# Will this change to a Trainium2 kernel pass its check?

The kernel runs 3 model parts in a row (loftr, citri, dsdec) on the 8 cores of one Trainium2 chip. It is written with Tile and Bass and kept as a source tree under src/, which a build step joins into one file. The check builds it, runs it in the instruction-level simulator with the race detector on, and compares the outputs with a reference. The source before the change passes.

## The change

~~~diff
--- a/src/citri/down.py
+++ b/src/citri/down.py
@@ -3,7 +3,7 @@
 from src.citri.plan import WDOWN
 from src.common import stream
 from src.common.gemm import block, product
-from src.common.ops import AF, OP, spread
+from src.common.ops import AF, OP
 W, BANK = 14, 5
 def begin(k, n):
     a = k.a
@@ -43,15 +43,6 @@
         nc.scalar.wait_ge(k.pe, n.pe + i + 1)
         nc.scalar.activation(out=a.psend[:, o, :], in_=out, func=AF.Identity, bias=a.vc2[:, at:at + 1]).then_inc(k.act, 1)
     return n._replace(pe=n.pe + len(blocks), act=n.act + len(blocks))
-def rest(k, n):
-    pool, a = k.nc.gpsimd, k.a
-    pool.wait_ge(k.dve, n.dve)
-    pool.wait_ge(k.pair.parts, HALF)
-    pool.tensor_tensor(a.yT[:], a.precv[:], spread(a.gl[:, 2, :], 2, 128), OP.mult).then_inc(k.pool, 1)
-    pool.wait_ge(k.pool, n.pool + 1)
-    z = a.yT[:].rearrange("p (h b) t -> p h b t", h=2)
-    pool.tensor_tensor(z, z, spread(a.y0o[:], 1, 2), OP.add).then_inc(k.pool, 1)
-    return n._replace(pool=n.pool + 2)
 def own(k, n, blocks):
     for o in blocks:
         ins = product(k, k.a.f32(6 + o // 4)[:, o % 4 * 128:o % 4 * 128 + 128], ((block(k.a.wdown, i, o), k.a.hid2[:, i, 0, 0:128]) for i in range(8)))
@@ -59,11 +50,20 @@
             ins.then_inc(k.pe, 1)
             n = n._replace(pe=n.pe + 1)
     return n
-def gated(k, n, pe, pool):
+def scaled(k, n, pe):
+    for o in range(8):
+        k.nc.scalar.wait_ge(k.pe, pe - 1 + o // 4)
+        k.nc.scalar.mul(k.a.yT[:, o, :], k.a.f32(6 + o // 4)[:, o % 4 * 128:o % 4 * 128 + 128], k.a.gl[:, 2, o:o + 1]).then_inc(k.act, 1)
+    return n._replace(act=n.act + 8)
+def gated(k, n, act):
     nc, a = k.nc, k.a
-    nc.vector.wait_ge(k.pool, pool)
+    nc.vector.wait_ge(k.pair.parts, HALF)
     for o in range(8):
-        nc.vector.wait_ge(k.pe, pe - 1 + o // 4)
-        nc.vector.scalar_tensor_tensor(a.y1T[:, o, :], a.f32(6 + o // 4)[:, o % 4 * 128:o % 4 * 128 + 128], a.gl[:, 2, o:o + 1], a.yT[:, o, :], OP.mult, OP.add).then_inc(k.dve, 1)
-    return n._replace(dve=n.dve + 8)
+        nc.vector.scalar_tensor_tensor(a.y1T[:, o, :], a.precv[:, o, :], a.gl[:, 2, o:o + 1], a.y0o[:, o % 4, :], OP.mult, OP.add).then_inc(k.dve, 1)
+    nc.vector.wait_ge(k.act, act)
+    for h in range(2):
+        s = slice(4 * h, 4 * h + 4)
+        nc.vector.wait_ge(k.dve, n.dve + 4 * h + 4)
+        nc.vector.tensor_tensor(a.y1T[:, s, :], a.y1T[:, s, :], a.yT[:, s, :], OP.add).then_inc(k.dve, 1)
+    return n._replace(dve=n.dve + 10)
 
--- a/src/citri/out.py
+++ b/src/citri/out.py
@@ -1,7 +1,7 @@
 def turn(k, n, dve, mark):
     nc, a = k.nc, k.a
     for b in range(8):
-        nc.tensor.wait_ge(k.dve, dve - 7 + b)
+        nc.tensor.wait_ge(k.dve, dve - 1 + b // 4)
         ins = nc.tensor.transpose(a.bf(6)[:, b * 128:b * 128 + 128], a.y1T[:, b, :], a.ident[:])
     ins.then_inc(k.pe, 1)
     nc.scalar.wait_ge(k.pe, n.pe + 1)
--- a/src/citri/plan.py
+++ b/src/citri/plan.py
@@ -1,8 +1,8 @@
-WUP, WDOWN, WSQ, WEX = 4, 6, 7, 8
+WUP, WDOWN, WSQ, WEX = 11, 13, 14, 15
 DENSE = (
-    "ones10 vc2 diag wup wdown wsq wex vr3 vc3 csb cs turn ub mu2 c2 c2q rs3 gb2 hid2 pat wq3 qs qpad whose "
+    "ones10 vc2 diag wup wdown wsq wex vr3 vc3 csb cs turn ub mu2 c2 c2q rs3 gb2 hid2 pat wq3 rot lat2 lat3 lat4 lat5 latT2 qs qpad whose "
 )
 PAIR = (
-    "ident brow pat y0o gb2 h3p psend vc2 wup wdown wsq ysb wgate wupg wuk wukT wkv lat0 lat1 lat2 lat3 lat4 lat5 rot latT0 latT1 "
+    "ident brow pat y0o gb2 h3p psend vc2 wdown wsq ysb wuk wukT wkv lat3 lat4 lat5 latT3 latT4 latT5 "
 )
 
--- a/src/common/arena.py
+++ b/src/common/arena.py
@@ -47,18 +47,18 @@
 ]
 W1 = [("wk", [128, 4, 512], BF), ("wv", [128, 4, 512], BF), ("wq", [128, 4, 512], BF), ("wo", [128, 4, 512], BF)]
 W1B = [("wdown", [128, 8, 1024], BF)]
+W1C = [("wupg", [128, 16, 384], BF)]
 W2 = [("wmup", [128, 4, 1024], BF), ("wmdown", [128, 8, 512], BF)]
 W2B = [("wgate", [128, 16, 384], BF), ("hidall", [128, 8, 144], BF), ("fall", [128, 8, 96], BF)]
 W3 = [("wup", [128, 8, 1024], BF)]
 W3B = [(f"wuv{b}", [128, 2048], BF) for b in range(4)]
-W4 = [("wupg", [128, 16, 384], BF)]
+W4 = [(f"latT{b}", [128, 4, 512], BF) for b in range(3)]
 DIAG = [("diag", [128, 8, 11, 128], BF)]
-DIAGB = [(f"latT{b}", [128, 4, 512], BF) for b in range(6)]
-OWN = [("wq3", [128, 16, 384], BF), ("wsq", [128, 8, 128], BF), ("wex", [128, 1024], BF), *((f"lat{b}", [128, 4, 512], BF) for b in range(6)),
+DIAGB = [("wq3", [128, 16, 384], BF), ("wo3", [128, 16, 256], BF)]
+DIAGC = [("wdown3", [128, 24, 256], BF)]
+OWN = [*((f"latT{b}", [128, 4, 512], BF) for b in range(3, 6)), ("wsq", [128, 8, 128], BF), ("wex", [128, 1024], BF), *((f"lat{b}", [128, 4, 512], BF) for b in range(6)),
        ("rot", [128, 6, 4, 64], BF),
        ("wkv", [128, 16, 72], BF), ("wuk", [128, 4, 2, 128], BF), ("wukT", [128, 2, 512], BF)]
-LATE = [("wdown3", [128, 24, 256], BF)]
-LATE2 = [("wo3", [128, 16, 256], BF)]
 def plan():
     spots, marks = {}, {}
     def put(mark, base, items, room=None):
@@ -75,15 +75,16 @@
     put("act3b", c, ACT3B, 12832)
     e = put("w1", d, W1)
     put("w1b", d, W1B, e - d)
+    put("w1c", d, W1C, e - d)
     f = put("w2", e, W2)
     put("w2b", e, W2B, f - e)
     h = put("w3", f, W3)
     put("w3b", f, W3B, h - f)
     f = put("w4", h, W4)
-    g = max(put("diag", f, DIAG), put("diagb", f, DIAGB))
+    g = put("diag", f, DIAG)
+    put("diagb", f, DIAGB, g - f)
+    put("diagc", f, DIAGC, 12288)
     put("own", g, OWN)
-    put("late", g, LATE, 12288)
-    put("late2", spots["rot"][0], LATE2, 9472)
     return spots, marks
 class Arena:
     def __init__(self, nc):
--- a/src/common/exchange.py
+++ b/src/common/exchange.py
@@ -1,7 +1,9 @@
 from src.common.cores import CHIP_ARMS, engines, target
 EVERY = [list(range(8))]
-def broadcast(tc, *moves):
+def broadcast(tc, *moves, before=None):
     with tc.collective(replica_groups=EVERY, shared_outs=[dst for dst, _, _ in moves], sems=len(moves)) as cc:
+        if before:
+            before()
         incs = [cc.remote_dma_broadcast_einops(dst, src, remote_sem=recv, **pattern) for (dst, src, pattern), recv in zip(moves, cc.sems)]
         for (dst, _, _), recv, inc in zip(moves, cc.sems, incs):
             cc.wait_inc(recv, inc, acquire=[dst])
--- a/src/dsdec/cache.py
+++ b/src/dsdec/cache.py
@@ -13,7 +13,7 @@
         for h in range(2):
             k.nc.tensor.wait_ge(*((k.dve, dve) if h else (k.act, act)))
             if h == 0:
-                stream.wait(k.nc.tensor, k, LAT + first + i)
+                stream.wait(k.nc.tensor, k, LAT[first + i])
             cols = [slice(128 * (2 * h + c), 128 * (2 * h + c) + 128) for c in range(2)]
             transposes.turn(k, pair[h], ((k.a.lat[first + i][:, j, cols[c]], c * 512 + j * 128) for c in range(2) for j in range(4))).then_inc(k.pe, 1)
     return n._replace(pe=n.pe + 2 * len(banks))
--- a/src/dsdec/load.py
+++ b/src/dsdec/load.py
@@ -4,18 +4,17 @@
     return tile[:, :, 0:352], k.ins["dsdec_w_" + name].rearrange("(b p) c -> p b c", p=128), ()
 def values(k, b):
     return k.a.wuv[b][:], k.ins["dsdec_w_uv"].rearrange("(b p) h e -> p b (h e)", p=128)[:, b], ()
-def second(k):
-    a, ins = k.a, k.ins
-    return [(a.wq3[:], ins["dsdec_w_q"].rearrange("(b p) c -> p b c", p=128), ()), (a.wuk[:], ins["dsdec_w_uk"].rearrange("(b p) h e -> p b h e", p=128), ()),
-            *(cache(k, b) for b in range(2))]
-def rest(k):
-    return [*(cache(k, b) for b in range(2, 6)), (k.a.rot[:], k.ins["dsdec_rot_past"].rearrange("b (p j) c -> p b j c", p=128), ())]
+def keys(k):
+    return k.a.wuk[:], k.ins["dsdec_w_uk"].rearrange("(b p) h e -> p b h e", p=128), ()
+def second(k, conv):
+    return [(k.a.wq3[:], k.ins["dsdec_w_q"].rearrange("(b p) c -> p b c", p=128), ((k.pe, conv),)),
+            (k.a.rot[:], k.ins["dsdec_rot_past"].rearrange("b (p j) c -> p b j c", p=128), ())]
 def latent(k):
     k.nc.sync.dma_start(out=k.a.wkv[:], in_=k.ins["dsdec_w_kv"].rearrange("(b p) c -> p b c", p=128)).then_inc(k.small.latent, 16)
 def third(k):
-    return [columns_of(k, k.a.wgate, "gate"), columns_of(k, k.a.wupg, "up")]
+    return [*(values(k, b) for b in range(4)), columns_of(k, k.a.wgate, "gate")]
 def fourth(k):
-    return [*(values(k, b) for b in range(4)), (k.a.wo3[:], k.ins["dsdec_w_o"].rearrange("(b p) c -> p b c", p=128), ())]
+    return [(k.a.wo3[:], k.ins["dsdec_w_o"].rearrange("(b p) c -> p b c", p=128), ()), columns_of(k, k.a.wupg, "up")]
 def sixth(k):
     w = k.ins["dsdec_w_down"].rearrange("(r i) c -> i r c", r=8)
     t = k.a.wdown3[:].rearrange("p (r o) c -> p r o c", o=3)
--- a/src/dsdec/plan.py
+++ b/src/dsdec/plan.py
@@ -1,11 +1,10 @@
-WQ, WUK, LAT, ROT, WGATE, WUP, WUV, WO, WDOWN = 9, 10, 11, 17, 18, 19, 20, 24, 25
+LAT, WUK, WQ, ROT, WUV, WGATE, WO, WUP, WDOWN = (1, 2, 3, 5, 6, 7), 8, 16, 17, 18, 22, 23, 24, 25
 GATE = (
-    "ident eps e2r sq sqb vc2 gl wex x3f x3 x3q xg vc3 r3 r3c ones10 wq3 wkv qn qr turn wukT rot rotT lat2 lat3 lat4 lat5 latT2 latT3 latT4 latT5 wgate wupg "
-    "wdown hid2 precv yT y0o y1T "
+    "ident eps e2r sq sqb vc2 gl wex x3f x3 x3q xg vc3 r3 r3c ones10 wq3 wkv qn qr turn wukT rot rotT wuv0 wuv1 wuv2 wuv3 wgate wdown hid2 precv yT y0o y1T "
 )
 ATTEND = (
     "ones5 ident eps qall qpad kvall latn lsq gc krt turn latT0 latT1 latT2 latT3 latT4 latT5 rotT newT P smx dg PT whose pn PTn lat0 lat1 lat2 lat3 lat4 lat5 ctxT wuv0 wuv1 wuv2 "
-    "wuv3 wo3 fall "
+    "wuv3 wo3 wupg fall "
 )
 PROJECT = (
     "ones5 wo3 mixall "
--- a/src/dsdec/query.py
+++ b/src/dsdec/query.py
@@ -57,7 +57,7 @@
     nc.vector.wait_ge(k.pe, n.pe + 2)
     nc.vector.tensor_copy(qs[0:64, 8:10], a.f32(0)[0:64, 0:96].rearrange("p (i s b) -> p i s b", i=2, s=8)).then_inc(mark, 1)
     return n._replace(pe=n.pe + 2)
-def scatter(k):
+def scatter(k, before):
     exchange.broadcast(k.tc, (k.a.kvall[:], k.a.kvs[:], dict(rearrange="R (S b) c -> S b R c")),
-                       (k.a.qall[:].rearrange("p r i b -> p r (i b)"), k.a.qs[:].rearrange("p s i b -> p (s i b)"), dict(rearrange="R p (S f) -> S p R f")))
+                       (k.a.qall[:].rearrange("p r i b -> p r (i b)"), k.a.qs[:].rearrange("p s i b -> p (s i b)"), dict(rearrange="R p (S f) -> S p R f")), before=before)
 
--- a/src/dsdec/vectors.py
+++ b/src/dsdec/vectors.py
@@ -35,8 +35,7 @@
         for i in range(3):
             k.nc.vector.memset(a.whose[32 * i:32 * i + 32, t, 3 * t + i:3 * t + i + 1], 1.0).then_inc(k.dve, 1)
     return n._replace(dve=n.dve + 7, pool=n.pool + 2)
-def pads(k, n):
-    for t in (k.a.wgate, k.a.wupg):
-        k.nc.gpsimd.memset(t[:, :, 352:384], 0.0).then_inc(k.pool, 1)
-    return n._replace(pool=n.pool + 2)
+def pad(k, n, w):
+    k.nc.gpsimd.memset(w[:, :, 352:384], 0.0).then_inc(k.pool, 1)
+    return n._replace(pool=n.pool + 1)
 
--- a/src/loftr/load.py
+++ b/src/loftr/load.py
@@ -1,6 +1,7 @@
 import concourse.bass as bass
 from src.citri import load as citri
 from src.common import consts, stream
+from src.dsdec import load as cache
 from src.dsdec import vectors as dsdec
 from src.loftr.plan import WQ
 def weights(k, *names):
@@ -28,7 +29,7 @@
     bias(sp, k.small.loftr, 3, "b_o")
     consts.rows(sp, k.small.loftr, a.vr1b, [ins["loftr_" + v] for v in ("g_m", "b_m", "b_mup", "b_mdown")])
     sp.wait_ge(k.small.values, 32)
-    stream.run(k, WQ, weights(k, "w_q", "w_o"))
+    stream.run(k, WQ, [*weights(k, "w_q"), *(cache.cache(k, b) for b in range(2))])
     citri.vectors(k)
     dsdec.vectors(k)
 def columns(k, n):
--- a/src/loftr/plan.py
+++ b/src/loftr/plan.py
@@ -1,7 +1,7 @@
-WQ, WO, WMUP, WMDOWN = range(4)
+WQ, WO, WMUP, WMDOWN = 0, 4, 9, 10
 STATE = (
-    "ident ones5 ones10 ones11 e0 eps edge x vr1 vr1b brow vc1 xh st1 mv1 rs1 hT neg ek kk vv qT sn sd wk wv wq wo vr2 vr2b vc2 gl vr3 "
-    "gc csb "
+    "ident ones5 ones10 ones11 e0 eps edge x vr1 vr1b brow vc1 xh st1 mv1 rs1 hT neg ek kk vv qT sn sd wk wv wq vr2 vr2b vc2 gl vr3 "
+    "gc csb lat0 lat1 latT0 latT1 "
 )
 DENSE = (
     "ident e0 eps edge sall sn sd qT neg mixT x brow wo x1b ones5 mu1 c1 c1q rs2 h2 gb1 vc1 wmup hid1 wmdown y0c y0o "
--- a/src/schedule.py
+++ b/src/schedule.py
@@ -28,6 +28,7 @@
         n = kv.activate(k, n, p.pe)
         n = kv.state(k, n, k.mark.state)
         n = query.project(k, n)
+        n = cache.latents(k, n, 0, ((2, 3, 0), (6, 7, 0)))
         n = load2.taps(k, n)
         n = load2.columns(k, n)
         n = load.columns(k, n)
@@ -38,13 +39,17 @@
     return n
 def second(k, n):
     a = k.a
-    with section(k, "dense", "0123", plan1.DENSE + plan2.DENSE, ("h3", 1, "h3 wuk lat0 lat1", "4567"), ("y0r", 3, "y0r")):
+    with section(k, "dense", "0123", plan1.DENSE + plan2.DENSE, ("h3", 1, "h3 wuk", "4567"), ("y0r", 3, "y0r")):
         stream.behind(k, 1)
         n = vectors.columns(k, n)
         n = mlp.bias(k, n)
         n = norm2.bias(k, n)
         n = conv.diagonals(k, n, range(8))
         n = down.begin(k, n)
+        stream.run(k, plan3.LAT[2], [load3.cache(k, 2)])
+        stream.run(k, plan1.WO, load.weights(k, "w_o"))
+        stream.run(k, plan3.LAT[3], [*(load3.cache(k, b) for b in range(3, 6)), load3.keys(k)])
+        n = cache.latents(k, n, 2, ((1, 6, 0),))
         n = state.total(k, n)
         n = query.mix(k, n)
         n = o = oproj.run(k, n)
@@ -62,18 +67,17 @@
         k.nc.vector.wait_ge(k.dve, n.dve)
         k.nc.vector.nop().then_inc(k.mark.h3, 1)
         n = u = up.run(k, n, True)
-        stream.run(k, plan3.WQ, load3.second(k))
+        stream.run(k, plan3.WQ, load3.second(k, c))
         close(k, n, "dense")
     k.tc.no_sync_barrier()
     return n, [u.act - 3 + b for b in range(4)]
 def half(k, n, free):
-    with section(k, "pair", "0123", plan2.PAIR, ("gate", 3, "e2s hid2", "4567")):
+    with section(k, "pair", "0123", plan2.PAIR, ("gate", 3, "e2s hid2 wup wgate", "4567")):
         stream.behind(k, 2)
         load3.latent(k)
-        stream.run(k, plan3.LAT + 2, load3.rest(k))
-        n = vectors.pads(k, n)
+        n = vectors.pad(k, n, k.a.wgate)
         n = cache.keys(k, n, 4)
-        n = cache.latents(k, n, 0, ((6, 7, 0), (6, 7, 1)))
+        n = cache.latents(k, n, 3, ((6, 7, 0), (5, 4, 0), (6, 7, 1)))
         before = n.act
         n = up.run(k, n, False, free, down.rows(k, n, before))
         n = n._replace(pe=n.pe + 1)
@@ -88,32 +92,28 @@
     a = k.a
     with section(k, "gate", "01234567", plan3.GATE, ("kvs", 1, "kvs"), ("qs", 2, "qs"), ("y1r", 1, "y1r")):
         stream.behind(k, 3)
-        stream.run(k, plan3.WGATE, load3.third(k))
+        stream.run(k, plan3.WUV, load3.third(k))
         n = down.own(k, n, range(6))
         n = gate.excite(k, n)
-        pool = down.rest(k, n).pool
         n = w = down.own(k, n, range(6, 8))
         n = gate.forward(k, n)
         n = f = query3.norm(k, n)
-        n = q = query3.project(k, n, f, k.mark.kvs)
+        n = h = down.scaled(k, n, w.pe)
+        n = query3.project(k, n, f, k.mark.kvs)
         n = query3.absorb(k, n, k.mark.qs)
         k.nc.tensor.wait_ge(k.mark.qs, 2)
-        n = g = down.gated(k, n._replace(pool=pool), w.pe, pool)
-        n = r = cache.rotary(k, n, (1, 2, 3))
-        n = s = cache.latents(k, n, 2, ((4, 5, 0),))
-        spots = ((0, 1, 0, r.dve - 1), (2, 3, r.act, r.dve))
-        before = n.pe
-        n = cache.copied(k, cache.turned(k, n, 3, spots), 3, spots, before)
-        n = cache.latents(k, n, 5, ((4, 5, 0),))
+        n = g = down.gated(k, n, h.act)
+        n = cache.rotary(k, n, (1, 2, 3))
         n = out2.turn(k, n, g.dve, k.mark.y1r)
         close(k, n, "gate")
     return n
 def fourth(k, n):
     with section(k, "attend", "0123456", plan3.ATTEND, ("mixs", 1, "mixs")):
         stream.behind(k, 4)
-        stream.run(k, plan3.WUV, load3.fourth(k))
+        stream.run(k, plan3.WO, load3.fourth(k))
         n = p = scores.pack(k, n)
         n = final.blank(k, n)
+        n = vectors.pad(k, n, k.a.wupg)
         k.nc.tensor.wait_ge(k.act, p.act)
         k.nc.tensor.wait_ge(k.dve, p.dve)
         n = u = scores.past(k, n, 0, range(5))
@@ -153,8 +153,9 @@
     gate.gather(k)
     stream.release(k)
     pair.parts(k, n)
-    n = third(k, n)
-    query3.scatter(k)
+    got = []
+    query3.scatter(k, lambda: got.append(third(k, n)))
+    (n,) = got
     stream.release(k)
     with solo(k, "rows1", k.y1[:, :], a.y1r[:]):
         rows.send(k, out2.places(k, k.y1), k.far.y1, k.sent.y1)
~~~

## Review

The diff moves latT0 to latT2 into W4, wupg into the W1 span, and wq3, wo3 and wdown3 onto the DIAG span in src/common/arena.py. Which bytes do the moved tiles now share, and with which older tiles?

~~~text
$ cat -n src/common/arena.py | sed -n '1,80p'
1	from src.common.ops import BF, F32
2	BASE, END = 16640, 229344
3	BANKS = 8
4	def lay(base, *items):
5	    out = {}
6	    for name, shape, dtype in items:
7	        size = 4 if dtype == F32 else 2
8	        for n in shape[1:]:
9	            size *= n
10	        out[name] = (base, shape, dtype)
11	        base += -(-size // 32) * 32
12	    return out, base
13	CONST = [
14	    ("ident", [128, 128], BF), ("ones5", [128, 128], BF), ("ones10", [128, 128], BF), ("ones11", [128, 128], BF),
15	    ("e0", [128, 182], BF), ("edge", [128, 4], F32), ("eps", [128, 4], F32), ("brow", [128, 4, 512], BF),
16	    ("vr1", [8, 128], BF), ("vr1b", [20, 128], BF), ("vc1", [128, 28], F32), ("vr2", [88, 128], BF), ("vr2b", [57, 128], BF), ("vc2", [128, 145], F32),
17	    ("vr3", [32, 128], BF), ("vc3", [128, 32], F32), ("turn", [64, 64], BF), ("gc", [6, 512], BF),
18	    ("whose", [96, 2, 6], BF), ("cs", [64, 2], F32), ("csb", [64, 2], BF),
19	]
20	ACT1 = [
21	    ("x", [128, 2, 512], BF), ("xh", [128, 2, 512], BF), ("st1", [128, 2, 6], F32), ("mv1", [128, 2, 2], F32), ("rs1", [128, 2], F32),
22	    ("hT", [128, 4, 182], BF), ("neg", [128, 2, 512], F32), ("ek", [128, 2, 512], BF), ("kk", [128, 2, 512], BF), ("vv", [128, 2, 4, 129], BF),
23	    ("ssend", [128, 4, 65], BF), ("sall", [128, 8, 260], BF), ("sn", [128, 4, 128], BF), ("sd", [128, 4, 128], BF),
24	    ("qT", [128, 4, 182], BF), ("mixT", [128, 4, 182], BF), ("x1b", [128, 4, 182], BF), ("c1", [128, 4, 182], BF), ("c1q", [128, 4, 182], BF),
25	    ("mu1", [128, 182], F32), ("rs2", [128, 182], F32), ("h2", [128, 4, 183], BF), ("gb1", [128, 8], F32), ("hid1", [128, 8, 182], BF),
26	]
27	KEEP = [("y0c", [128, 4, 182], BF), ("y0o", [128, 4, 128], BF), ("y0r", [128, 2, 512], BF)]
28	ACT2 = [
29	    ("ub", [128, 8, 128], BF), ("c2", [128, 8, 128], BF), ("c2q", [128, 8, 128], BF), ("mu2", [128, 128], F32), ("rs3", [128, 128], F32),
30	    ("h3", [128, 8, 129], BF), ("gb2", [128, 8], F32), ("h3p", [128, 8, 129], BF),
31	    ("hid2", [128, 8, 2, 132], BF), ("pat", [128, 14], BF), ("precv", [128, 8, 128], BF), ("yT", [128, 8, 128], BF), ("ysb", [128, 8], BF),
32	    ("e2s", [128, 121], BF), ("e2r", [128, 8, 121], BF), ("sq", [128, 4], F32), ("sqb", [128, 1], BF), ("gl", [128, 3, 8], F32),
33	    ("y1T", [128, 8, 128], BF), ("y1r", [128, 1024], BF),
34	]
35	ACT3 = [
36	    ("x3f", [128, 8, 48], F32), ("x3", [128, 8, 48], BF), ("x3q", [128, 8, 48], BF), ("xg", [128, 16, 48], BF), ("r3", [128, 48], F32), ("r3c", [48, 1], F32),
37	    ("qn", [128, 2, 48], BF), ("qr", [64, 2, 48], BF), ("qs", [128, 8, 10, 6], BF), ("qall", [128, 8, 10, 6], BF), ("qpad", [128, 5, 6, 32], BF),
38	    ("kvs", [48, 72], BF), ("kvall", [6, 8, 72], BF), ("latn", [6, 576], BF), ("lsq", [6, 4], F32), ("krt", [64, 6], BF),
39	    ("newT", [128, 5, 6], BF), ("P", [96, 2, 512], BF), ("smx", [96, 2, 8], F32), ("dg", [96, 2, 96], BF), ("PT", [128, 2, 4, 96], BF), ("pn", [96, 2, 6], BF), ("PTn", [6, 2, 96], BF), ("ctxT", [128, 4, 96], BF),
40	    ("y2T", [128, 16, 48], BF), *((f"y2r{q}", [48, 512], BF) for q in range(4)), ("rotT", [64, 6, 512], BF),
41	]
42	PSEND = [("psend", [128, 8, 128], BF)]
43	ACT3B = [
44	    ("mixs", [128, 16, 6], BF), ("mixall", [128, 8, 96], BF), ("os", [128, 2, 48], BF), ("oall", [128, 8, 96], BF),
45	    ("xn", [128, 16, 48], F32), ("xnq", [128, 16, 48], BF), ("xg2", [128, 16, 48], BF), ("r4", [128, 48], F32),
46	    ("gt", [128, 3, 48], F32), ("tt", [128, 3, 48], F32), ("ut", [128, 3, 48], F32), ("hid3", [128, 3, 48], BF), ("fs", [128, 96], BF),
47	]
48	W1 = [("wk", [128, 4, 512], BF), ("wv", [128, 4, 512], BF), ("wq", [128, 4, 512], BF), ("wo", [128, 4, 512], BF)]
49	W1B = [("wdown", [128, 8, 1024], BF)]
50	W2 = [("wmup", [128, 4, 1024], BF), ("wmdown", [128, 8, 512], BF)]
51	W2B = [("wgate", [128, 16, 384], BF), ("hidall", [128, 8, 144], BF), ("fall", [128, 8, 96], BF)]
52	W3 = [("wup", [128, 8, 1024], BF)]
53	W3B = [(f"wuv{b}", [128, 2048], BF) for b in range(4)]
54	W4 = [("wupg", [128, 16, 384], BF)]
55	DIAG = [("diag", [128, 8, 11, 128], BF)]
56	DIAGB = [(f"latT{b}", [128, 4, 512], BF) for b in range(6)]
57	OWN = [("wq3", [128, 16, 384], BF), ("wsq", [128, 8, 128], BF), ("wex", [128, 1024], BF), *((f"lat{b}", [128, 4, 512], BF) for b in range(6)),
58	       ("rot", [128, 6, 4, 64], BF),
59	       ("wkv", [128, 16, 72], BF), ("wuk", [128, 4, 2, 128], BF), ("wukT", [128, 2, 512], BF)]
60	LATE = [("wdown3", [128, 24, 256], BF)]
61	LATE2 = [("wo3", [128, 16, 256], BF)]
62	def plan():
63	    spots, marks = {}, {}
64	    def put(mark, base, items, room=None):
65	        got, end = lay(base, *items)
66	        assert room is None or end <= base + room, (mark, end - base, room)
67	        spots.update(got)
68	        marks[mark] = end
69	        return end
70	    a = put("const", BASE, CONST)
71	    b = max(put("act1", a, ACT1), put("act3", a, ACT3))
72	    c = put("keep", b, KEEP)
73	    d = put("act2", c, ACT2)
74	    put("psend", spots["c2"][0], PSEND, 2048)
75	    put("act3b", c, ACT3B, 12832)
76	    e = put("w1", d, W1)
77	    put("w1b", d, W1B, e - d)
78	    f = put("w2", e, W2)
79	    put("w2b", e, W2B, f - e)
80	    h = put("w3", f, W3)
~~~

Lines 48-61 show sizes, taking 2 bytes each: wq3 12288 plus wo3 8192 fit in diag 22528, and wupg 12288 lies on wk, wv, wq and the head of wdown. Hazards: wq3 load against diag reads, wupg against wdown, moved latents against banks, nested third, stream numbers. In what order does src/schedule.py issue them?

~~~text
$ cat -n src/schedule.py | sed -n '12,91p'
12	from src.dsdec import mlp as mlp3
13	from src.dsdec import oproj as oproj3
14	from src.dsdec import plan as plan3
15	from src.dsdec import query as query3
16	from src.loftr import kv, load, mlp, norm, oproj, out, query, state
17	from src.loftr import plan as plan1
18	def first(k):
19	    with section(k, "state", "01234567", plan1.STATE, ("state", 4, "ssend")):
20	        load.start(k)
21	        n = consts.fixed(k, START)
22	        k.nc.tensor.wait_ge(k.dve, 1)
23	        consts.warm(k, 3, 60)
24	        n, ready = norm.run(k, n)
25	        n = p = kv.project(k, n, ready)
26	        consts.warm(k, 5, 12)
27	        n = kv.counts(k, n)
28	        n = kv.activate(k, n, p.pe)
29	        n = kv.state(k, n, k.mark.state)
30	        n = query.project(k, n)
31	        n = load2.taps(k, n)
32	        n = load2.columns(k, n)
33	        n = load.columns(k, n)
34	        n = consts.means(k, n)
35	        n = state.blank(k, n)
36	        consts.warm(k, 3, 24)
37	        close(k, n, "state")
38	    return n
39	def second(k, n):
40	    a = k.a
41	    with section(k, "dense", "0123", plan1.DENSE + plan2.DENSE, ("h3", 1, "h3 wuk lat0 lat1", "4567"), ("y0r", 3, "y0r")):
42	        stream.behind(k, 1)
43	        n = vectors.columns(k, n)
44	        n = mlp.bias(k, n)
45	        n = norm2.bias(k, n)
46	        n = conv.diagonals(k, n, range(8))
47	        n = down.begin(k, n)
48	        n = state.total(k, n)
49	        n = query.mix(k, n)
50	        n = o = oproj.run(k, n)
51	        n = mlp.norm(k, n)
52	        n = mlp.up(k, n)
53	        n = vectors.turn(k, n)
54	        n = mlp.down(k, n)
55	        stream.run(k, plan1.WMUP, load.weights(k, "w_mup", "w_mdown"))
56	        stream.run(k, plan2.WUP, load2.second(k, o.pe))
57	        n, ready = conv.edges(k, n)
58	        n = conv.run(k, n, ready, lambda n: out.copy(k, out.turn(k, n), n.pe + 1, k.mark.y0r))
59	        c = n.pe
60	        n = vectors.blank(k, n)
61	        n = norm2.run(k, n, c)
62	        k.nc.vector.wait_ge(k.dve, n.dve)
63	        k.nc.vector.nop().then_inc(k.mark.h3, 1)
64	        n = u = up.run(k, n, True)
65	        stream.run(k, plan3.WQ, load3.second(k))
66	        close(k, n, "dense")
67	    k.tc.no_sync_barrier()
68	    return n, [u.act - 3 + b for b in range(4)]
69	def half(k, n, free):
70	    with section(k, "pair", "0123", plan2.PAIR, ("gate", 3, "e2s hid2", "4567")):
71	        stream.behind(k, 2)
72	        load3.latent(k)
73	        stream.run(k, plan3.LAT + 2, load3.rest(k))
74	        n = vectors.pads(k, n)
75	        n = cache.keys(k, n, 4)
76	        n = cache.latents(k, n, 0, ((6, 7, 0), (6, 7, 1)))
77	        before = n.act
78	        n = up.run(k, n, False, free, down.rows(k, n, before))
79	        n = n._replace(pe=n.pe + 1)
80	        n = gate.sums(k, n, k.mark.gate)
81	        m, act = n, n.act
82	        n = down.partial(k, n, range(1), act)
83	        n = gate.squeeze(k, n, k.mark.gate)
84	        n = down.partial(k, n, range(1, 8), act)
85	        close(k, n, "pair")
86	    return n
87	def third(k, n):
88	    a = k.a
89	    with section(k, "gate", "01234567", plan3.GATE, ("kvs", 1, "kvs"), ("qs", 2, "qs"), ("y1r", 1, "y1r")):
90	        stream.behind(k, 3)
91	        stream.run(k, plan3.WGATE, load3.third(k))
~~~

Lines 55-65 show WMUP, WUP and WQ runs late in dense, with c = n.pe taken after conv.run. The change puts LAT and WO runs ahead of these. How does src/common/stream.py, imported in the diff, count runs, waits, behind and release, and on which engine?

~~~text
$ cat -n src/common/stream.py | sed -n '1,70p'
1	from src.common.kernel import RING
2	def run(k, first, loads):
3	    sp = k.nc.sync
4	    for i, (out, src, credits) in enumerate(loads, first):
5	        if i >= RING:
6	            sp.wait_ge(k.ring[i % RING], 16 * (i // RING))
7	        for sem, value in credits:
8	            sp.wait_ge(sem, value)
9	        sp.dma_start(out=out, in_=src).then_inc(k.ring[i % RING], 16)
10	def landed(k, i):
11	    return k.ring[i % RING], 16 * (i // RING + 1)
12	def wait(engine, k, i):
13	    engine.wait_ge(*landed(k, i))
14	def release(k):
15	    k.tc.no_sync_barrier()
16	    k.nc.gpsimd.nop().then_inc(k.go, 1)
17	    k.tc.no_sync_barrier()
18	def behind(k, i):
19	    k.nc.sync.wait_ge(k.go, i)
~~~

The same diff lines name section, close and the stream calls in src/schedule.py. Which lines of src/ define section and call stream.run, stream.wait, stream.behind and stream.release, and which definitions decide the tile and bank ownership?

~~~text
$ grep -rnE 'def (section|close|solo|run|latents|turned|copied|rotary|keys|broadcast|diagonals|fixed|warm|product|taps|begin|columns|total)\(|stream\.(run|wait|behind|release|wait_all)|LAT\b|WUK\b|WUV\b' src
src/citri/down.py:8:def begin(k, n):
src/citri/down.py:25:            stream.wait(nc.tensor, k, WDOWN)
src/citri/norm.py:4:def run(k, n, pe):
src/citri/gate.py:20:    stream.wait(nc.tensor, k, WSQ)
src/citri/gate.py:38:    stream.wait(nc.tensor, k, WEX)
src/citri/conv.py:5:def diagonals(k, n, blocks):
src/citri/conv.py:24:def run(k, n, ready, half):
src/citri/up.py:7:def run(k, n, own, free=(), between=None):
src/citri/load.py:10:def taps(k, n):
src/citri/load.py:14:def columns(k, n):
src/schedule.py:42:        stream.behind(k, 1)
src/schedule.py:55:        stream.run(k, plan1.WMUP, load.weights(k, "w_mup", "w_mdown"))
src/schedule.py:56:        stream.run(k, plan2.WUP, load2.second(k, o.pe))
src/schedule.py:65:        stream.run(k, plan3.WQ, load3.second(k))
src/schedule.py:71:        stream.behind(k, 2)
src/schedule.py:73:        stream.run(k, plan3.LAT + 2, load3.rest(k))
src/schedule.py:90:        stream.behind(k, 3)
src/schedule.py:91:        stream.run(k, plan3.WGATE, load3.third(k))
src/schedule.py:113:        stream.behind(k, 4)
src/schedule.py:114:        stream.run(k, plan3.WUV, load3.fourth(k))
src/schedule.py:140:def run(k):
src/schedule.py:144:    stream.release(k)
src/schedule.py:151:    stream.release(k)
src/schedule.py:154:    stream.release(k)
src/schedule.py:158:    stream.release(k)
src/schedule.py:178:    stream.release(k)
src/schedule.py:180:        stream.behind(k, 5)
src/schedule.py:181:        stream.run(k, plan3.WDOWN, load3.sixth(k))
src/common/sections.py:2:def section(k, name, banks, names, *ready):
src/common/sections.py:5:def solo(k, mark, *tensors):
src/common/sections.py:7:def close(k, n, name):
src/common/gemm.py:1:def product(k, out, pieces, start=True, stop=True, shared=False):
src/common/stream.py:2:def run(k, first, loads):
src/common/consts.py:7:def fixed(k, n):
src/common/consts.py:22:def warm(k, bank, count):
src/common/exchange.py:3:def broadcast(tc, *moves):
src/loftr/norm.py:40:def run(k, n):
src/loftr/query.py:8:    stream.wait(nc.tensor, k, WQ)
src/loftr/mlp.py:30:    stream.wait(nc.tensor, k, WMUP)
src/loftr/mlp.py:44:    stream.wait(nc.tensor, k, WMDOWN)
(64 lines in all)
~~~

stream.py lines 2-9 issue loads on the sync engine, index i waiting for the earlier holder of its ring place. Line 36 of src/schedule.py warms bank 3 after the new latents call on banks 2, 3, 6 and 7. In src/dsdec/cache.py, who writes and drains those banks, behind which waits?

~~~text
$ cat -n src/dsdec/cache.py | sed -n '1,60p'
1	from src.common import stream
2	from src.dsdec.plan import LAT, ROT, WUK
3	from src.common import transposes
4	def keys(k, n, bank):
5	    nc, a = k.nc, k.a
6	    stream.wait(nc.tensor, k, WUK)
7	    transposes.turn(k, bank, ((a.wuk[:, c, h, :], h * 512 + c * 128) for h in range(2) for c in range(4))).then_inc(k.pe, 1)
8	    nc.vector.wait_ge(k.pe, n.pe + 1)
9	    nc.vector.tensor_copy(a.wukT[:].rearrange("p h c -> p (h c)"), a.bf(bank)).then_inc(k.dve, 1)
10	    return n._replace(pe=n.pe + 1, dve=n.dve + 1)
11	def turned(k, n, first, banks):
12	    for i, (*pair, act, dve) in enumerate(banks):
13	        for h in range(2):
14	            k.nc.tensor.wait_ge(*((k.dve, dve) if h else (k.act, act)))
15	            if h == 0:
16	                stream.wait(k.nc.tensor, k, LAT + first + i)
17	            cols = [slice(128 * (2 * h + c), 128 * (2 * h + c) + 128) for c in range(2)]
18	            transposes.turn(k, pair[h], ((k.a.lat[first + i][:, j, cols[c]], c * 512 + j * 128) for c in range(2) for j in range(4))).then_inc(k.pe, 1)
19	    return n._replace(pe=n.pe + 2 * len(banks))
20	def copied(k, n, first, banks, pe):
21	    nc = k.nc
22	    for i, (*pair, _, _) in enumerate(banks):
23	        for h, (engine, copy, sem) in enumerate(((nc.scalar, nc.scalar.copy, k.act), (nc.vector, nc.vector.tensor_copy, k.dve))):
24	            engine.wait_ge(k.pe, pe + 2 * i + h + 1)
25	            copy(k.a.latT[first + i][:, 2 * h:2 * h + 2, :].rearrange("p c s -> p (c s)"), k.a.bf(pair[h])).then_inc(sem, 1)
26	    return n._replace(act=n.act + len(banks), dve=n.dve + len(banks))
27	def latents(k, n, first, banks):
28	    banks = [(x, y, n.act + left, n.dve + left) for x, y, left in banks]
29	    return copied(k, turned(k, n, first, banks), first, banks, n.pe)
30	def rotary(k, n, banks):
31	    nc, a = k.nc, k.a
32	    stream.wait(nc.tensor, k, ROT)
33	    for i in range(3):
34	        bank = a.bf(banks[i])
35	        transposes.turn(k, banks[i], ((a.rot[:, 2 * i + b, j, :], b * 512 + j * 128) for b in range(2) for j in range(4))).then_inc(k.pe, 1)
36	        engine, copy, sem = ((nc.scalar, nc.scalar.copy, k.act) if i == 1 else (nc.vector, nc.vector.tensor_copy, k.dve))
37	        engine.wait_ge(k.pe, n.pe + i + 1)
38	        copy(a.rotT[:, 2 * i:2 * i + 2, :].rearrange("p b s -> p (b s)"), bank[0:64, :]).then_inc(sem, 1)
39	    return n._replace(pe=n.pe + 3, act=n.act + 1, dve=n.dve + 2)
~~~

The earlier result shows consts.warm is called at schedule.py lines 23, 26 and 36 with banks 3, 5 and 3. Which engine does src/common/consts.py make write that bank, and does it wait for a drain of bank 3 before it?

~~~text
$ cat -n src/common/consts.py | sed -n '1,60p'
1	import math
2	import concourse.bass as bass
3	import numpy as np
4	from src.common import transposes
5	from src.common.ops import AF, OP
6	from src.loftr.config import EPS, EPS_MIX, ROWS, SMALL
7	def fixed(k, n):
8	    nc, a = k.nc, k.a
9	    for t, v in ((a.ones5[:], 1 / 512), (a.brow[:], 0.0), (a.e0[:], 0.0)):
10	        nc.vector.memset(t, v).then_inc(k.dve, 1)
11	    nc.vector.wait_ge(k.dve, n.dve + 3)
12	    for t, v in ((a.e0[0:1, :], 1.0), *((a.eps[:, i:i + 1], v) for i, v in enumerate((EPS, EPS_MIX, EPS_MIX * SMALL, math.log(SMALL))))):
13	        nc.vector.memset(t, v).then_inc(k.dve, 1)
14	    nc.gpsimd.memset(a.ident[:], 0.0).then_inc(k.pool, 1)
15	    nc.gpsimd.wait_ge(k.pool, n.pool + 1)
16	    nc.gpsimd.affine_select(out=a.ident[:], in_=a.ident[:], compare_op=OP.not_equal, fill=1.0, base=0, pattern=[[-1, 128]], channel_multiplier=1).then_inc(k.pool, 1)
17	    return n._replace(dve=n.dve + 8, pool=n.pool + 2)
18	def means(k, n):
19	    for t, v in ((k.a.ones10[:], 1 / 1024), (k.a.ones11[:], 1 / 2048)):
20	        k.nc.vector.memset(t, v).then_inc(k.dve, 1)
21	    return n._replace(dve=n.dve + 2)
22	def warm(k, bank, count):
23	    for i in range(count):
24	        k.nc.tensor.matmul(k.a.f32(bank)[:, 0:128], k.a.ones5[:], k.a.ones5[:], start=True, stop=True)
25	def edges(k, engine, pid):
26	    table = np.ones((8, 128, 4), np.float32)
27	    own = np.zeros(256, np.float32)
28	    for first, count, before, after in ROWS:
29	        own[first + before:first + count - after] = 1
30	    table[:, :, 0], table[:, :, 1] = own[:128], own[128:]
31	    table[0, :, 2] = 0
32	    table[7, :, 3] = 0
33	    masks = k.nc.inline_tensor(table, name="masks")
34	    engine.dma_start(out=k.a.edge[:], in_=masks[bass.ds(pid, 1), :, :].rearrange("o p f -> (o p) f")).then_inc(k.small.edge, 16)
35	def rows(engine, sem, tile, vectors):
36	    at = 0
37	    for v in vectors:
38	        flat = v.rearrange("(r c) -> r c", c=128) if len(v.shape) == 1 else v.rearrange("j (b c) -> (j b) c", c=128)
39	        engine.dma_start(out=tile[at:at + flat.shape[0], :], in_=flat).then_inc(sem, 16)
40	        at += flat.shape[0]
41	def turn(k, n, rows, count, bank, out):
42	    nc, a = k.nc, k.a
43	    transposes.turn(k, bank, ((rows[0:count, :], 0),)).then_inc(k.pe, 1)
44	    nc.scalar.wait_ge(k.pe, n.pe + 1)
45	    nc.scalar.activation(out=out, in_=a.bf(bank)[:, 0:count], func=AF.Copy).then_inc(k.act, 1)
46	    return n._replace(pe=n.pe + 1, act=n.act + 1)
~~~

The taps and columns calls at schedule.py lines 31-32 stand between the new latents call and the warm call. Which banks do they use in src/citri/load.py, and does the tensor engine wait there for a count that covers the latents copies?

~~~text
$ cat -n src/citri/load.py | sed -n '1,45p'
1	from src.common import consts
2	def second(k, o):
3	    a, ins = k.a, k.ins
4	    up, down = (ins[f"citri_w_{v}0"].rearrange("(b p) c -> p b c", p=128) for v in ("up", "down"))
5	    return [*((a.wup[:, 4 * i:4 * i + 4, :], up[:, 4 * i:4 * i + 4, :], ()) for i in range(2)), (a.wdown[:], down, ((k.pe, o),)),
6	            (a.wsq[:], ins["citri_w_sq0"].rearrange("(b p) c -> p b c", p=128), ()), (a.wex[:], ins["citri_w_ex0"][:, :], ())]
7	def vectors(k):
8	    consts.rows(k.nc.sync, k.small.taps, k.a.vr2, [k.ins["citri_taps0"]])
9	    consts.rows(k.nc.sync, k.small.citri, k.a.vr2b, [k.ins["citri_" + v] for v in ("g_a0", "b_a0", "b_up0", "b_down0", "b_sq0", "b_ex0", "ls0")])
10	def taps(k, n):
11	    k.nc.tensor.wait_ge(k.small.taps, 16)
12	    k.nc.tensor.wait_ge(k.act, n.act)
13	    return consts.turn(k, n, k.a.vr2, 88, 7, k.a.vc2[:, 0:88])
14	def columns(k, n):
15	    k.nc.tensor.wait_ge(k.small.citri, 112)
16	    n = consts.turn(k, n, k.a.vr2b, 49, 2, k.a.vc2[:, 88:137])
17	    k.nc.scalar.wait_ge(k.act, n.act)
18	    k.nc.scalar.mul(k.a.gl[:, 0, :], k.a.vc2[:, 129:137], 0.5).then_inc(k.act, 1)
19	    return n._replace(act=n.act + 1)
~~~

src/citri/load.py lines 11-13 wait for k.small.taps and k.act, not for k.dve, then turn into bank 7, which src/dsdec/cache.py lines 23-25 have the vector engine drain; the consts.py warm lines hold no wait. Do the src/ definitions of transposes.turn, bf and f32, and the RING value, add an order or a separate bank address?

~~~text
$ grep -rnE 'tensor\.transpose\(|def (bf|f32|turn)\(|RING =|banks?\[|psum|return self\.bank|tensor\.wait_ge\(k\.dve|\.view|BANKS' src
src/citri/norm.py:13:    nc.tensor.wait_ge(k.dve, n.dve)
src/citri/gate.py:21:    nc.tensor.wait_ge(k.dve, n.dve)
src/citri/conv.py:4:BANKS = (0, 1, 7)
src/citri/conv.py:29:        out = a.f32(BANKS[s // 3])[:, (s % 3) * CONV_N:(s % 3 + 1) * CONV_N]
src/citri/conv.py:39:    bank = a.f32(BANKS[i])[:, 0:m * CONV_N].rearrange("p (b c) -> p b c", b=m)
src/citri/conv.py:41:        out.append((bank[:, :, first:first + n], slice(3 * i, 3 * i + m), slice(at, at + n), m))
src/citri/out.py:1:def turn(k, n, dve, mark):
src/citri/out.py:4:        nc.tensor.wait_ge(k.dve, dve - 7 + b)
src/citri/out.py:5:        ins = nc.tensor.transpose(a.bf(6)[:, b * 128:b * 128 + 128], a.y1T[:, b, :], a.ident[:])
src/schedule.py:22:        k.nc.tensor.wait_ge(k.dve, 1)
src/schedule.py:118:        k.nc.tensor.wait_ge(k.dve, p.dve)
src/common/arena.py:3:BANKS = 8
src/common/arena.py:97:        self.bank = [nc.alloc_psum_tensor(f"bank{i}", [128, 512], F32) for i in range(BANKS)]
src/common/arena.py:99:        return [getattr(self, n)[:] for n in names.split()] + [self.bank[int(b)][:] for b in banks]
src/common/arena.py:100:    def f32(self, i):
src/common/arena.py:101:        return self.bank[i][:]
src/common/arena.py:102:    def bf(self, i):
src/common/arena.py:103:        return self.bank[i][:].bitcast(BF)
src/common/consts.py:41:def turn(k, n, rows, count, bank, out):
src/common/transposes.py:1:def turn(k, bank, pieces):
src/common/transposes.py:4:        ins = k.nc.tensor.transpose(k.a.bf(bank)[0:m, at:at + n], src, k.a.ident[0:n, 0:n])
src/common/kernel.py:7:RING = 8
src/loftr/norm.py:21:    nc.tensor.wait_ge(k.dve, n.dve + 1)
src/loftr/query.py:32:                nc.tensor.wait_ge(k.dve, n.dve - 1 + i)
src/loftr/kv.py:9:            out = a.f32(banks[t])[:m, :]
src/loftr/kv.py:38:    nc.tensor.wait_ge(k.dve, n.dve)
src/loftr/mlp.py:16:    nc.tensor.wait_ge(k.dve, n.dve)
src/loftr/out.py:5:def turn(k, n):
src/loftr/oproj.py:16:        nc.tensor.wait_ge(k.dve, n.dve - 1 + h)
src/dsdec/latent.py:12:    nc.tensor.transpose(a.bf(0)[0:64, 24:30], kv[:, 512:576], a.ident[0:6, 0:6])
src/dsdec/latent.py:13:    nc.tensor.wait_ge(k.dve, n.dve + 1)
src/dsdec/latent.py:15:        ins = nc.tensor.transpose(a.bf(0)[:, c * 6:c * 6 + 6], a.latn[:, c * 128:c * 128 + 128], a.ident[0:6, 0:6])
src/dsdec/latent.py:23:    nc.tensor.wait_ge(k.dve, n.dve - 1)
src/dsdec/query.py:46:    nc.tensor.wait_ge(k.dve, n.dve - 1)
src/dsdec/query.py:52:    nc.tensor.wait_ge(k.dve, n.dve)
src/dsdec/final.py:20:        nc.tensor.wait_ge(k.dve, n.dve + q + 2)
src/dsdec/vectors.py:13:def turn(k, n):
src/dsdec/weights.py:13:def turn(k, n, t, dve):
src/dsdec/weights.py:16:    nc.tensor.wait_ge(k.dve, dve)
src/dsdec/weights.py:18:        nc.tensor.matmul(bank[:, j * 96:j * 96 + 96], a.P[:, t, j * 128:j * 128 + 128], a.dg[:, t, :], start=True, stop=True)
(53 lines in all)
~~~

The stream grep listed section at line 2 and close at line 7 of src/common/sections.py. The diff puts third, with its section, inside the collective of broadcast. What do section and close build, and could the nesting or the tile lists order or refuse the bank 7 accesses?

~~~text
$ cat -n src/common/sections.py | sed -n '1,30p'
1	CLOSERS = 4
2	def section(k, name, banks, names, *ready):
3	    done = {(getattr(k.fin, name), CLOSERS): k.a.pick(names, banks)} | {(getattr(k.mark, m), value): k.a.pick(*what) for m, value, *what in ready}
4	    return k.tc.tile_critical(name=name, done=done)
5	def solo(k, mark, *tensors):
6	    return k.tc.tile_critical(name=mark, done={(getattr(k.mark, mark), 1): list(tensors)})
7	def close(k, n, name):
8	    for engine, sem, count in ((k.nc.tensor, k.pe, n.pe), (k.nc.scalar, k.act, n.act), (k.nc.vector, k.dve, n.dve), (k.nc.gpsimd, k.pool, n.pool)):
9	        engine.wait_ge(sem, count)
10	        engine.nop().then_inc(getattr(k.fin, name), 1)
~~~

sections.py lines 2-10 make a section a tile_critical whose engines close on counts; transposes.py and arena.py lines 100-103 show one shared bank, no wait. Does lib/concourse say whether a tile_critical may stand inside an open collective, as the new third does?

~~~text
$ grep -rnE 'def (collective|tile_critical|__enter__|__exit__|remote_dma_broadcast_einops|wait_inc|no_sync_barrier)\b|class .*(Collective|Critical)|nested|inside a (collective|critical)|cannot be nested' lib/concourse
(library or docs, not printed)
~~~

The stream grep placed src/schedule.py's run at line 140 and its releases at lines 144 to 178, which the nested third now stands among. In what order do the sections, the releases and the collectives follow, and does a release that a nested engine waits for still come before it?

~~~text
$ cat -n src/schedule.py | sed -n '108,187p'
108	        n = out2.turn(k, n, g.dve, k.mark.y1r)
109	        close(k, n, "gate")
110	    return n
111	def fourth(k, n):
112	    with section(k, "attend", "0123456", plan3.ATTEND, ("mixs", 1, "mixs")):
113	        stream.behind(k, 4)
114	        stream.run(k, plan3.WUV, load3.fourth(k))
115	        n = p = scores.pack(k, n)
116	        n = final.blank(k, n)
117	        k.nc.tensor.wait_ge(k.act, p.act)
118	        k.nc.tensor.wait_ge(k.dve, p.dve)
119	        n = u = scores.past(k, n, 0, range(5))
120	        n = latent.norm(k, n)
121	        n = scores.past(k, n, 1, range(2))
122	        n = latent.rotary(k, n)
123	        n = m = weights.maximum(k, n, 0, u.pe)
124	        n = v = scores.past(k, n, 1, range(2, 5))
125	        n = w = scores.new(k, n._replace(dve=m.dve - 2))._replace(dve=m.dve)
126	        n = e = weights.powers(k, n, 0, m.dve)
127	        n = q = weights.late(k, n, 0, w.pe, m.dve)
128	        n = x = weights.maximum(k, n, 1, v.pe)
129	        n = f = weights.factors(k, n, 0, q.act)
130	        n = weights.powers(k, n, 1, x.dve)
131	        n = z = weights.late(k, n, 1, w.pe, x.dve)
132	        n = weights.turn(k, n, 0, f.dve)
133	        n = g = weights.factors(k, n, 1, z.act)
134	        n = weights.turn(k, n, 1, g.dve)
135	        n = context.context(k, n)
136	        n = context.mix(k, n, k.mark.mixs)
137	        consts.warm(k, 3, 24)
138	        close(k, n, "attend")
139	    return n
140	def run(k):
141	    a = k.a
142	    n = first(k)
143	    state.gather(k)
144	    stream.release(k)
145	    n, free = second(k, n)
146	    with solo(k, "rows0", k.y0[:, :], a.y0r[:]):
147	        rows.send(k, out.places(k, k.y0), k.far.y0, k.sent.y0)
148	        k.nc.gpsimd.nop().then_inc(k.mark.rows0, 1)
149	    k.tc.no_sync_barrier()
150	    pair.norm(k)
151	    stream.release(k)
152	    n = half(k, n, free)
153	    gate.gather(k)
154	    stream.release(k)
155	    pair.parts(k, n)
156	    n = third(k, n)
157	    query3.scatter(k)
158	    stream.release(k)
159	    with solo(k, "rows1", k.y1[:, :], a.y1r[:]):
160	        rows.send(k, out2.places(k, k.y1), k.far.y1, k.sent.y1)
161	        k.nc.gpsimd.nop().then_inc(k.mark.rows1, 1)
162	    k.tc.no_sync_barrier()
163	    with solo(k, "y0", k.y0[:, :], a.y0r[:]):
164	        rows.keep(k, out.places(k, k.y0), k.own.y0)
165	        rows.landed(k, k.y0, k.far.y0, 3, (k.own.y0, 48), k.mark.y0)
166	    rows.store(k, k.y0[:, :], k.outs[0][:, :])
167	    n = fourth(k, n)
168	    with solo(k, "y1", k.y1[:, :], a.y1r[:]):
169	        rows.keep(k, out2.places(k, k.y1), k.own.y1)
170	        rows.landed(k, k.y1, k.far.y1, 2, (k.own.y1, 32), k.mark.y1)
171	    sent = oproj3.gather_mix(k)
172	    rows.store(k, k.y1[0:512, :], k.outs[1][0:512, :], sent)
173	    with section(k, "project", "34", plan3.PROJECT, ("os", 1, "os")):
174	        n = oproj3.oproj(k, n, k.mark.os)
175	        consts.warm(k, 3, 32)
176	        close(k, n, "project")
177	    oproj3.gather_o(k)
178	    stream.release(k)
179	    with section(k, "mlp", "2356", plan3.MLP, ("hid3", 1, "hid3")):
180	        stream.behind(k, 5)
181	        stream.run(k, plan3.WDOWN, load3.sixth(k))
182	        n = mlp3.norm(k, n)
183	        n = mlp3.gate(k, n, k.mark.hid3)
184	        consts.warm(k, 6, 24)
185	        close(k, n, "mlp")
186	    sent = mlp3.gather_hidden(k)
187	    rows.store(k, k.y1[512:1024, :], k.outs[1][512:1024, :], sent)
~~~

The grep of lib/concourse pointed to tile_rust.pyi lines 297-323 and 849 and named a nested flag; schedule.py lines 154-157 put the release before third and scatter. Do the docs pages state whether a critical section may stand inside an open collective, and what the entry waits for?

~~~text
$ grep -rnE 'tc\.collective|collective.*(critical|shared_outs|handshake|entry|inside|ready|body)|critical.*collective|shared_outs' docs
(library or docs, not printed)
~~~

The docs lines tell of opening a collective and its wait outside a section; the reads of bank 1 and 6 in dense and wq3 against diag stay open. Does the check report the unordered bank 7 access?

## Verdict

1. The change moves latents 0 and 1 into first(), between query.project and taps (schedule.py:30-31), with banks (2,3) and (6,7).
2. In cache.py:11-29 the scalar engine drains banks 2 and 6 on k.act, and the vector engine drains banks 3 and 7 on k.dve.
3. taps (load.py:10-13) makes the tensor engine wait for k.small.taps and k.act at n.act, then transpose vr2 into bank 7 (consts.py:43). The n.act wait covers the bank 6 copy. The vector copy of bank 7 waits for the fourth latents transpose (k.pe) and nothing makes taps wait for it. arena.py:100-103 gives one address per bank, and transposes.turn takes no wait by itself in the printed line. Bank 7 fires: a tensor write against a vector read.
4. warm(k, 3, 24) (consts.py:22-24) likewise holds no wait before writing bank 3; load.columns of loftr was not read, so this one is open.
5. Sizes: wupg 12288 fits 16384; wq3 plus wo3 is 20480, within diag's 22528. Closed.
6. Stream numbers: release and behind keep their order, and ring 8 waits name earlier loads. No cycle was seen.
7. Open: third inside the collective, wq3 against diag (credit c, conv.run unread), banks in dense and pair. Step 3 weighs most: likely a data race.

Forecast: data race.

## The check

~~~text
tile_stack_loftr_citri_dsdec.py: 49 modules, 1616 lines
E   concourse.bass_interp.WorkerRaceCondition: Worker process crashed during simulation: 1 (exit code 1), 2 (exit code 1), 3 (exit code 1), 4 (exit code 1), 5 (exit code 1), 6 (exit code 1), 7 (exit code 1), 8 (exit code 1)
E   Worker 1 raised bass_rust.PsumBankConflict: PSUM bank conflict (core 0): PE WRITE(bank3) and the earlier DVE READ(bank3) both use PSUM bank 3, partitions 0-31, and nothing orders them: the earlier instruction is DVE instruction #31 and engine PE is only synchronized with DVE instructions through #30. Two engines may not access one 2048-byte PSUM bank within the same 32-partition quadrant at the same time, reads included and whether or not their bytes overlap (here partitions 0-127 on DVE and 0-127 on PE): the bank is one single-ported RAM per partition and the hardware does not arbitrate. On trn2 the NEFF runs to completion and NRT reports TRAINIUM_NC_ERROR_TYPE_PSUM_COLLISION (NRT_EXEC_COMPLETED_WITH_ERR, code 1004), a colliding read can return corrupted data and a colliding Activation or DVE write is mostly dropped; measured for every pairing of a PE write, an Activation read or write and a DVE read or write in one block, clean across quadrants and across banks. Order the two with a semaphore wait, or put them on different banks. (neuron-cc's scheduler fences such pairs, in a p
E   Prior Instruction I-599 : DVE TensorCopy wait:S[at_pe]>=13 out=[dt.bfloat16@timed_kernel/latT0_222_set+1024:[[2048, 128], [1, 1024]]] in=[dt.bfloat16@bank3_set:[[1024, 128], [1, 1024]]]  update:S[at_dve]++1 layer=timed_kernel
E   Current Instruction I-623 :  PE Matmult out=[dt.float32@bank3_set:[[512, 128], [1, 128]]] in=[dt.bfloat16@timed_kernel/ones5_95_set:[[128, 128], [1, 128]], dt.bfloat16@timed_kernel/ones5_95_set:[[128, 128], [1, 128]]] start_tensor_calc=True stop_tensor_calc=True tile_size=(128, 128) tile_position=(0, 0)  layer=timed_kernel
E   Prior READ AP: PhysicalAccessPattern(ap=[[1024, 128], [1, 1024]], offset=0, dtype=dt.bfloat16, dynamic_ap_info=None, memref='bank3', memsetref='bank3_set', shape_register=None, bass_ap=None)
E   Current WRITE AP: PhysicalAccessPattern(ap=[[512, 128], [1, 128]], offset=0, dtype=dt.float32, dynamic_ap_info=None, memref='bank3', memsetref='bank3_set', shape_register=None, bass_ap=None)
E   Prior Instruction Traceback:
E     File "test_sim_stack_loftr_citri_dsdec.py", line 1161, in test_tile_stack_loftr_citri_dsdec
E       _rtest()
E     File "test_sim_stack_loftr_citri_dsdec.py", line 867, in test_tile_stack_loftr_citri_dsdec
E       _ret = tile_stack_loftr_citri_dsdec_kernel(tc, ins, outs)
E     File "src/main.py:9, in tile_stack_loftr_citri_dsdec_kernel
E       schedule__run(common_kernel__Kernel(tc, ins, outs))
E     File "src/schedule.py:142, in schedule__run
E       n = schedule__first(k)
E     File "src/schedule.py:31, in schedule__first
E       n = dsdec_cache__latents(k, n, 0, ((2, 3, 0), (6, 7, 0)))
E     File "src/dsdec/cache.py:29, in dsdec_cache__latents
E       return dsdec_cache__copied(k, dsdec_cache__turned(k, n, first, banks), first, banks, n.pe)
E     File "src/dsdec/cache.py:25, in dsdec_cache__copied
E       copy(k.a.latT[first + i][:, 2 * h:2 * h + 2, :].rearrange("p c s -> p (c s)"), k.a.bf(pair[h])).then_inc(sem, 1)
E   Current Instruction Traceback:
E     File "test_sim_stack_loftr_citri_dsdec.py", line 1161, in test_tile_stack_loftr_citri_dsdec
E       _rtest()
E     File "test_sim_stack_loftr_citri_dsdec.py", line 867, in test_tile_stack_loftr_citri_dsdec
E       _ret = tile_stack_loftr_citri_dsdec_kernel(tc, ins, outs)
E     File "src/main.py:9, in tile_stack_loftr_citri_dsdec_kernel
E       schedule__run(common_kernel__Kernel(tc, ins, outs))
E     File "src/schedule.py:142, in schedule__run
E       n = schedule__first(k)
E     File "src/schedule.py:37, in schedule__first
E       common_consts__warm(k, 3, 24)
E     File "src/common/consts.py:24, in common_consts__warm
E       k.nc.tensor.matmul(k.a.f32(bank)[:, 0:128], k.a.ones5[:], k.a.ones5[:], start=True, stop=True)
E   (The other workers' errors are in this exception's `raised`, and on stderr.)
1 failed
~~~

## Finding the cause

The check answered yes to a race, and worker 1 named bank 3: the warm matmul of src/schedule.py:37 against the vector copy of src/dsdec/cache.py:25. Do the other workers in check.log name bank 7 or other pairs of instructions?

~~~text
$ grep -rnE 'PSUM bank conflict|(Prior|Current) Instruction I-|Worker [0-9]+ raised|S\[at_dve\]>=' check.log
463:E   Worker 1 raised bass_rust.PsumBankConflict: PSUM bank conflict (core 0): PE WRITE(bank3) and the earlier DVE READ(bank3) both use PSUM bank 3, partitions 0-31, and nothing orders them: the earlier instruction is DVE instruction #31 and engine PE is only synchronized with DVE instructions through #30. Two engine
465:E   Prior Instruction I-599 : DVE TensorCopy wait:S[at_pe]>=13 out=[dt.bfloat16@timed_kernel/latT0_222_set+1024:[[2048, 128], [1, 1024]]] in=[dt.bfloat16@bank3_set:[[1024, 128], [1, 1024]]]  update:S[at_dve]++1 layer=timed_kernel
466:E   Current Instruction I-623 :  PE Matmult out=[dt.float32@bank3_set:[[512, 128], [1, 128]]] in=[dt.bfloat16@timed_kernel/ones5_95_set:[[128, 128], [1, 128]], dt.bfloat16@timed_kernel/ones5_95_set:[[128, 128], [1, 128]]] start_tensor_calc=True stop_tensor_calc=True tile_size=(128, 128) tile_position=(0, 0)  layer=
~~~

Between taps and warm at src/schedule.py:37 stands load.columns. In src/loftr/load.py, which banks does columns turn into, and does the tensor engine wait there on k.dve at all?

~~~text
$ cat -n src/loftr/load.py | sed -n '20,50p'
20	    act.wait_ge(k.dve, 2)
21	    for i, (sem, w, b) in enumerate(((k.small.keys, "w_k", "b_k"), (k.small.values, "w_v", "b_v"))):
22	        act.wait_ge(k.small.issued, i)
23	        ((out, src, _),) = weights(k, w)
24	        act.dma_start(out=out, in_=src).then_inc(sem, 16)
25	        bias(act, sem, i, b)
26	    act.preload_act_table_set("natural_log_exp_and_others")
27	    sp.wait_ge(k.dve, 2)
28	    bias(sp, k.small.loftr, 2, "b_q")
29	    bias(sp, k.small.loftr, 3, "b_o")
30	    consts.rows(sp, k.small.loftr, a.vr1b, [ins["loftr_" + v] for v in ("g_m", "b_m", "b_mup", "b_mdown")])
31	    sp.wait_ge(k.small.values, 32)
32	    stream.run(k, WQ, [*weights(k, "w_q"), *(cache.cache(k, b) for b in range(2))])
33	    citri.vectors(k)
34	    dsdec.vectors(k)
35	def columns(k, n):
36	    k.nc.tensor.wait_ge(k.small.loftr, 96)
37	    return consts.turn(k, n, k.a.vr1b, 20, 6, k.a.vc1[:, 8:28])
~~~

The diff leaves src/loftr/query.py just ahead of the new latents call. Which banks does project drain, on which engines, and do the counts it returns cover these drains for the first latents waits on k.act and k.dve?

~~~text
$ cat -n src/loftr/query.py | sed -n '1,45p'
1	from src.common import stream
2	from src.common.ops import AF, OP
3	from src.loftr.config import NP, SMALL
4	from src.loftr.plan import WQ
5	from src.common.gemm import block, product
6	def project(k, n):
7	    nc, a = k.nc, k.a
8	    stream.wait(nc.tensor, k, WQ)
9	    nc.tensor.wait_ge(k.small.loftr, 96)
10	    for h in range(2):
11	        for b in (2 * h, 2 * h + 1):
12	            out = a.f32(4 + h)[:, (b % 2) * NP:(b % 2) * NP + NP]
13	            ins = product(k, out, [(block(a.brow, 2, b), a.e0[:])] + [(block(a.wq, i, b), a.hT[:, i, :]) for i in range(4)])
14	        ins.then_inc(k.pe, 1)
15	    for h in range(2):
16	        nc.vector.wait_ge(k.pe, n.pe + h + 1)
17	        nc.vector.tensor_scalar(a.neg[:, h, 0:2 * NP], a.f32(4 + h)[:, 0:2 * NP], 0.0, None, OP.min).then_inc(k.dve, 1)
18	    for h in range(2):
19	        ek = a.ek[:, h, 0:2 * NP]
20	        nc.scalar.wait_ge(k.dve, n.dve + h + 1)
21	        nc.scalar.activation(out=ek, in_=a.neg[:, h, 0:2 * NP], func=AF.Exp).then_inc(k.act, 1)
22	        nc.vector.wait_ge(k.act, n.act + h + 1)
23	        out = a.qT[:, 2 * h:2 * h + 2, :].rearrange("p b c -> p (b c)")
24	        nc.vector.scalar_tensor_tensor(out, a.f32(4 + h)[:, 0:2 * NP], 0.0, ek, OP.max, OP.add).then_inc(k.dve, 1)
25	    return n._replace(pe=n.pe + 2, act=n.act + 2, dve=n.dve + 4)
26	def mix(k, n):
27	    nc, a = k.nc, k.a
28	    for h in range(2):
29	        for i, (w, bank) in enumerate(((a.sd, 3), (a.sn, 1))):
30	            if h == 0:
31	                nc.tensor.wait_ge(k.act, n.act - 1 + i)
32	                nc.tensor.wait_ge(k.dve, n.dve - 1 + i)
33	            for g in (2 * h, 2 * h + 1):
34	                ins = nc.tensor.matmul(a.f32(bank + h)[:, (g % 2) * NP:(g % 2) * NP + NP], w[:, g, :], a.qT[:, g, :], start=True, stop=True)
35	            ins.then_inc(k.pe, 1)
36	        den = a.neg[:, h, 0:2 * NP]
37	        nc.scalar.wait_ge(k.pe, n.pe + 2 * h + 1)
38	        nc.scalar.activation(out=den, in_=a.f32(3 + h)[:, 0:2 * NP], func=AF.Ln, scale=SMALL, bias=a.eps[:, 2:3]).then_inc(k.act, 1)
39	        nc.scalar.wait_ge(k.act, n.act + 2 * h + 1)
40	        nc.scalar.activation(out=den, in_=den, func=AF.Exp, scale=-1.0, bias=a.eps[:, 3:4]).then_inc(k.act, 1)
41	        nc.vector.wait_ge(k.pe, n.pe + 2 * h + 2)
42	        nc.vector.wait_ge(k.act, n.act + 2 * h + 2)
43	        nc.vector.tensor_tensor(a.mixT[:, 2 * h:2 * h + 2, :].rearrange("p b c -> p (b c)"), a.f32(1 + h)[:, 0:2 * NP], den, OP.mult).then_inc(k.dve, 1)
44	    return n._replace(pe=n.pe + 4, act=n.act + 4, dve=n.dve + 2)
~~~

The new dense latents call uses banks 1 and 6, followed by state.total and query.mix. Does src/loftr/state.py use bank 1 or bank 6 there, and which tensor waits stand before its first write?

~~~text
$ cat -n src/loftr/state.py | sed -n '1,45p'
1	from src.common import exchange
2	from src.common.ops import AF
3	from src.common.gemm import product
4	def blank(k, n):
5	    k.nc.gpsimd.memset(k.a.sn[:], 0.0).then_inc(k.pool, 1)
6	    k.nc.gpsimd.memset(k.a.sd[:], 0.0).then_inc(k.pool, 1)
7	    return n._replace(pool=n.pool + 2)
8	def gather(k):
9	    exchange.broadcast(k.tc, (k.a.sall[:], k.a.ssend[:].rearrange("p g c -> p (g c)"), exchange.GATHER))
10	def total(k, n):
11	    nc, a = k.nc, k.a
12	    out = a.f32(0)[:, 0:260]
13	    product(k, out, ((a.ident[:], a.sall[:, r, :]) for r in range(8))).then_inc(k.pe, 1)
14	    p = out.rearrange("p (g c) -> p g c", g=4)
15	    nc.scalar.wait_ge(k.pe, n.pe + 1)
16	    nc.vector.wait_ge(k.pe, n.pe + 1)
17	    nc.scalar.activation(out=a.sd[0:64, :, 0:64], in_=p[0:64, :, 64:65].broadcast_to([64, 4, 64]), func=AF.Copy).then_inc(k.act, 1)
18	    nc.vector.tensor_copy(a.sd[64:128, :, 64:128], p[64:128, :, 0:1].broadcast_to([64, 4, 64])).then_inc(k.dve, 1)
19	    nc.scalar.activation(out=a.sn[0:64, :, 0:64], in_=p[0:64, :, 0:64], func=AF.Copy).then_inc(k.act, 1)
20	    nc.vector.tensor_copy(a.sn[64:128, :, 64:128], p[64:128, :, 1:65]).then_inc(k.dve, 1)
21	    return n._replace(pe=n.pe + 1, act=n.act + 2, dve=n.dve + 2)
~~~

loftr columns turns into bank 6 without a k.dve wait, and query.mix waits on both counts after total. The changed pair section drains banks 4 to 7. Which banks does src/citri/up.py write next, behind which waits?

~~~text
$ cat -n src/citri/up.py | sed -n '1,50p'
1	from src.citri.config import ORDER, SUM, VEC
2	from src.citri.pair import HALF
3	from src.citri.plan import WUP
4	from src.common import stream
5	from src.common.gemm import block, product
6	from src.common.ops import AF, OP
7	def run(k, n, own, free=(), between=None):
8	    nc, a = k.nc, k.a
9	    x, j, width = (a.h3, 0, 129) if own else (a.h3p, 1, 128)
10	    if not own:
11	        nc.tensor.wait_ge(k.pair.h3, HALF)
12	    for o in range(8):
13	        out = a.f32(o % 4)
14	        if o >= 4 or not own:
15	            nc.tensor.wait_ge(k.act, n.act + o - 3 if o >= 4 else free[o])
16	        ready = [[(k.dve, n.dve - 7 + i), stream.landed(k, WUP + b // 4)] if own and o == 0 else [] for i, b in enumerate(ORDER)]
17	        product(k, out[:, 0:width], ((block(a.wup, b, o), x[:, i, 0:width], *ready[i]) for i, b in enumerate(ORDER))).then_inc(k.pe, 1)
18	        if own:
19	            at = VEC["b_up"] + o
20	            nc.vector.wait_ge(k.pe, n.pe + o + 1)
21	            nc.vector.tensor_tensor(a.gb2[:, o:o + 1], out[:, 128:129], a.vc2[:, at:at + 1], OP.add).then_inc(k.dve, 1)
22	            nc.scalar.wait_ge(k.dve, n.dve + o + 1)
23	        nc.scalar.wait_ge(k.pe, n.pe + o + 1)
24	        with nc.allow_low_precision(reason="sums of 128 positions as operands of PE"):
25	            nc.scalar.activation(out=a.hid2[:, o, j, 0:128], in_=out[:, 0:128], func=AF.Gelu_apprx_tanh, bias=a.gb2[:, o:o + 1],
26	                                 accum_out=a.hid2[:, o, j, SUM:SUM + 1]).then_inc(k.act, 1)
27	        if between:
28	            between(o)
29	    return n._replace(pe=n.pe + 8, act=n.act + 8, dve=n.dve + (8 if own else 0))
~~~

The changed load gives wq3 the credit of k.pe at conv, the n.pe that src/schedule.py takes after conv.run, and wq3 overwrites diag. In src/citri/conv.py, are the diag reads by the tensor engine inside that count?

~~~text
$ cat -n src/citri/conv.py | sed -n '1,60p'
1	from src.citri.config import CONV_N, FIRST, ORDER, OWN_IN, OWN_OUT, TAPS
2	from src.common.ops import OP, spread
3	from src.common.gemm import product
4	BANKS = (0, 1, 7)
5	def diagonals(k, n, blocks):
6	    for b in blocks:
7	        taps = k.a.vc2[:, 0:88].rearrange("p (j b) -> p j b", b=8)[:, :, b]
8	        k.nc.gpsimd.affine_select(out=k.a.diag[:, b], in_=spread(taps, 2, 128), compare_op=OP.is_equal, fill=0.0, base=0,
9	                                  pattern=[[0, TAPS], [-1, 128]], channel_multiplier=1).then_inc(k.pool, 1)
10	    return n._replace(pool=n.pool + len(blocks))
11	def edges(k, n):
12	    nc, a = k.nc, k.a
13	    early, late = (128, 5, 2), (122, 6, 3)
14	    for engine, sem, h, (first, m, e) in ((nc.gpsimd, k.pool, 0, early), (nc.gpsimd, k.pool, 0, late), (nc.vector, k.dve, 1, early), (nc.gpsimd, k.pool, 1, late)):
15	        cols = a.y0c[:, 2 * h:2 * h + 2, first:first + m]
16	        engine.wait_ge(*((k.act, n.act) if h else (k.dve, n.dve)))
17	        engine.tensor_scalar(cols, cols, a.edge[:, e:e + 1], None, OP.mult).then_inc(sem, 1)
18	    at = 0
19	    for first, m in OWN_IN:
20	        nc.gpsimd.tensor_copy(a.y0o[:, :, at:at + m], a.y0c[:, :, first:first + m]).then_inc(k.pool, 1)
21	        at += m
22	    ready = (((k.pool, n.pool + 2),), ((k.pool, n.pool + 3), (k.dve, n.dve + 1)))
23	    return n._replace(dve=n.dve + 1, pool=n.pool + 5), ready
24	def run(k, n, ready, half):
25	    nc, a = k.nc, k.a
26	    for s, b in enumerate(ORDER):
27	        for sem, value in ready[s // 4] if s % 4 == 0 else ():
28	            nc.tensor.wait_ge(sem, value)
29	        out = a.f32(BANKS[s // 3])[:, (s % 3) * CONV_N:(s % 3 + 1) * CONV_N]
30	        ins = product(k, out, ((a.diag[:, b, j, :], a.y0c[:, b % 4, FIRST + j:FIRST + j + CONV_N]) for j in range(TAPS)))
31	        if s in (2, 5, 7):
32	            ins.then_inc(k.pe, 1)
33	            n = n._replace(pe=n.pe + 1)
34	        if s == 4:
35	            n = half(n)
36	    return n
37	def parts(a, i):
38	    out, at, m = [], 0, (3, 3, 2)[i]
39	    bank = a.f32(BANKS[i])[:, 0:m * CONV_N].rearrange("p (b c) -> p b c", b=m)
40	    for first, n in OWN_OUT:
41	        out.append((bank[:, :, first:first + n], slice(3 * i, 3 * i + m), slice(at, at + n), m))
42	        at += n
43	    return out
~~~

The changed scaled and gated in src/citri/down.py read banks 6 and 7, precv, y0o and yT in new places. Which banks and waits do begin, rows, partial and own show, and does any of them clash with latents in the pair section?

~~~text
$ cat -n src/citri/down.py | sed -n '1,70p'
1	from src.citri.config import NEXT, SUM, VEC
2	from src.citri.pair import HALF
3	from src.citri.plan import WDOWN
4	from src.common import stream
5	from src.common.gemm import block, product
6	from src.common.ops import AF, OP
7	W, BANK = 14, 5
8	def begin(k, n):
9	    a = k.a
10	    k.nc.gpsimd.memset(a.pat[:, 0:6], 1.0).then_inc(k.pool, 1)
11	    k.nc.gpsimd.memset(a.pat[:, 6:7], 128.0).then_inc(k.pool, 1)
12	    k.nc.gpsimd.memset(a.pat[:, 7:14], 0.0).then_inc(k.pool, 1)
13	    k.nc.sync.dma_start(out=a.brow[0:1, 0:2, :].rearrange("o i c -> o (i c)"), in_=k.ins["citri_b_down0"].rearrange("(o c) -> o c", o=1)).then_inc(k.small.bdown, 16)
14	    return n._replace(pool=n.pool + 3)
15	def rows(k, n, act):
16	    nc, a = k.nc, k.a
17	    out = [a.f32(BANK)[:, o * W:o * W + W] for o in range(8)]
18	    def piece(i):
19	        nc.tensor.wait_ge(k.act, act + i + 1)
20	        for o in range(8):
21	            ins = nc.tensor.matmul(out[o], block(a.wdown, i, o), a.hid2[:, i, :, NEXT.start:SUM + 1:2], start=False, stop=i == 7, skip_group_check=True)
22	        return ins
23	    def between(o):
24	        if o == 0:
25	            stream.wait(nc.tensor, k, WDOWN)
26	            nc.tensor.wait_ge(k.small.bdown, 16)
27	            for i in range(8):
28	                nc.tensor.matmul(out[i], a.brow[:, i // 4, i % 4 * 128:i % 4 * 128 + 128], a.pat[:], start=i == 0, stop=False, skip_group_check=True)
29	        elif o > 1:
30	            piece(o - 2)
31	        if o == 7:
32	            piece(6)
33	            piece(7).then_inc(k.pe, 1)
34	    return between
35	def partial(k, n, blocks, act):
36	    nc, a = k.nc, k.a
37	    for i, o in enumerate(blocks):
38	        out = a.f32(o % 4)[:, 0:128]
39	        if o >= 4:
40	            nc.tensor.wait_ge(k.act, act + o - 3)
41	        product(k, out, ((block(a.wdown, i, o), a.hid2[:, i, 1, 0:128]) for i in range(8))).then_inc(k.pe, 1)
42	        at = VEC["b_down"] + o
43	        nc.scalar.wait_ge(k.pe, n.pe + i + 1)
44	        nc.scalar.activation(out=a.psend[:, o, :], in_=out, func=AF.Identity, bias=a.vc2[:, at:at + 1]).then_inc(k.act, 1)
45	    return n._replace(pe=n.pe + len(blocks), act=n.act + len(blocks))
46	def own(k, n, blocks):
47	    for o in blocks:
48	        ins = product(k, k.a.f32(6 + o // 4)[:, o % 4 * 128:o % 4 * 128 + 128], ((block(k.a.wdown, i, o), k.a.hid2[:, i, 0, 0:128]) for i in range(8)))
49	        if o % 4 == 3:
50	            ins.then_inc(k.pe, 1)
51	            n = n._replace(pe=n.pe + 1)
52	    return n
53	def scaled(k, n, pe):
54	    for o in range(8):
55	        k.nc.scalar.wait_ge(k.pe, pe - 1 + o // 4)
56	        k.nc.scalar.mul(k.a.yT[:, o, :], k.a.f32(6 + o // 4)[:, o % 4 * 128:o % 4 * 128 + 128], k.a.gl[:, 2, o:o + 1]).then_inc(k.act, 1)
57	    return n._replace(act=n.act + 8)
58	def gated(k, n, act):
59	    nc, a = k.nc, k.a
60	    nc.vector.wait_ge(k.pair.parts, HALF)
61	    for o in range(8):
62	        nc.vector.scalar_tensor_tensor(a.y1T[:, o, :], a.precv[:, o, :], a.gl[:, 2, o:o + 1], a.y0o[:, o % 4, :], OP.mult, OP.add).then_inc(k.dve, 1)
63	    nc.vector.wait_ge(k.act, act)
64	    for h in range(2):
65	        s = slice(4 * h, 4 * h + 4)
66	        nc.vector.wait_ge(k.dve, n.dve + 4 * h + 4)
67	        nc.vector.tensor_tensor(a.y1T[:, s, :], a.y1T[:, s, :], a.yT[:, s, :], OP.add).then_inc(k.dve, 1)
68	    return n._replace(dve=n.dve + 10)
~~~

conv.py lines 30-33 count the last diag read, so c covers wq3. In the pair section down.py lines 25-28 write bank 5 after a WDOWN wait, and up.py lines 11 and 15 wait for pair.h3 and free[0]. Does src/citri/pair.py, imported there, let pair.h3 order the bank 5 scalar copy?

~~~text
$ cat -n src/citri/pair.py | sed -n '1,50p'
1	from src.common import exchange
2	from src.common.sections import solo
3	HALF = 16
4	def norm(k):
5	    with solo(k, "pair", k.a.h3[:], k.a.h3p[:]):
6	        exchange.to_partner(k, ((k.mark.h3, 1),), k.a.h3p[:], k.a.h3[:], k.pair.h3, k.pair.credit)
7	        k.nc.gpsimd.nop().then_inc(k.mark.pair, 1)
8	    k.tc.no_sync_barrier()
9	def parts(k, n):
10	    with solo(k, "parts", k.a.psend[:], k.a.precv[:]):
11	        exchange.to_partner(k, ((k.pair.credit, HALF), (k.act, n.act)), k.a.precv[:], k.a.psend[:], k.pair.parts)
12	        k.nc.gpsimd.nop().then_inc(k.mark.parts, 1)
13	    k.tc.no_sync_barrier()
~~~

src/citri/pair.py lines 4-7 show pair.h3 raised by the partner exchange after mark.h3; no printed line makes it depend on the bank 5 scalar copy, so that pair stays open. Does a k.dve wait in taps, ahead of warm on the tensor engine, remove the reported conflict, and does the check then report another?

The message names the vector copy of bank 3 into latT0 (src/dsdec/cache.py:25) and the warm matmul into bank 3 (src/common/consts.py:24), both in first(). The new latents call drains banks 2 and 6 on the scalar engine and banks 3 and 7 on the vector engine. After it, taps (src/citri/load.py:11-12) waits for k.small.taps and for k.act at n.act; columns of citri and of loftr wait on small semaphores, and warm waits on nothing. So the tensor engine knows the vector engine through #30 and the copy is #31. The bank 7 copy is likewise unordered with the transpose of taps. The inserted latents call in src/schedule.py set it off, since taps and warm lack a k.dve wait.

~~~diff
--- a/src/citri/load.py
+++ b/src/citri/load.py
@@ -10,6 +10,7 @@
 def taps(k, n):
     k.nc.tensor.wait_ge(k.small.taps, 16)
     k.nc.tensor.wait_ge(k.act, n.act)
+    k.nc.tensor.wait_ge(k.dve, n.dve)
     return consts.turn(k, n, k.a.vr2, 88, 7, k.a.vc2[:, 0:88])
 def columns(k, n):
     k.nc.tensor.wait_ge(k.small.citri, 112)
~~~

The bank 3 conflict goes, and bank 7 is ordered by the same wait, because n.dve counts both vector copies. The check then likely passes; if it fails, the likeliest report is bank 5 in the pair section, where rows writes after a scalar copy without a wait found in the printed lines.

~~~text
tile_stack_loftr_citri_dsdec.py: 49 modules, 1617 lines
E   concourse.bass_interp.WorkerRaceCondition: Worker process crashed during simulation: 5 (exit code 1)
E   Worker 5 raised bass_rust.PsumBankConflict: PSUM bank conflict (core 4): PE WRITE(bank5) and the earlier Activation READ(bank5) both use PSUM bank 5, partitions 0-31, and nothing orders them: the earlier instruction is Activation instruction #75 and engine PE is only synchronized with Activation instructions through #74. Two engines may not access one 2048-byte PSUM bank within the same 32-partition quadrant at the same time, reads included and whether or not their bytes overlap (here partitions 0-127 on Activation and 0-127 on PE): the bank is one single-ported RAM per partition and the hardware does not arbitrate. On trn2 the NEFF runs to completion and NRT reports TRAINIUM_NC_ERROR_TYPE_PSUM_COLLISION (NRT_EXEC_COMPLETED_WITH_ERR, code 1004), a colliding read can return corrupted data and a colliding Activation or DVE write is mostly dropped; measured for every pairing of a PE write, an Activation read or write and a DVE read or write in one block, clean across quadrants and across banks. Order the two with a semaphore wait, or put them on different banks. (neuron-cc's schedul
E   Prior Instruction I-2584 : ACT TensorCopy wait:S[at_pe]>=58 out=[dt.bfloat16@timed_kernel/latT4_230_set:[[2048, 128], [1, 1024]]] in=[dt.bfloat16@bank5_set:[[1024, 128], [1, 1024]]]  update:S[at_act]++1 layer=timed_kernel
E   Current Instruction I-2605 :  PE Matmult wait:S[small_bdown]>=16 out=[dt.float32@bank5_set:[[512, 128], [1, 14]]] in=[dt.bfloat16@timed_kernel/pat_181_set:[[14, 128], [1, 14]], dt.bfloat16@timed_kernel/brow_101_set:[[2048, 128], [1, 128]]] start_tensor_calc=True stop_tensor_calc=False tile_size=(128, 128) tile_position=(0, 0)  layer=timed_kernel
E   Prior READ AP: PhysicalAccessPattern(ap=[[1024, 128], [1, 1024]], offset=0, dtype=dt.bfloat16, dynamic_ap_info=None, memref='bank5', memsetref='bank5_set', shape_register=None, bass_ap=None)
E   Current WRITE AP: PhysicalAccessPattern(ap=[[512, 128], [1, 14]], offset=0, dtype=dt.float32, dynamic_ap_info=None, memref='bank5', memsetref='bank5_set', shape_register=None, bass_ap=None)
E   Prior Instruction Traceback:
E     File "test_sim_stack_loftr_citri_dsdec.py", line 1161, in test_tile_stack_loftr_citri_dsdec
E       _rtest()
E     File "test_sim_stack_loftr_citri_dsdec.py", line 867, in test_tile_stack_loftr_citri_dsdec
E       _ret = tile_stack_loftr_citri_dsdec_kernel(tc, ins, outs)
E     File "src/main.py:9, in tile_stack_loftr_citri_dsdec_kernel
E       schedule__run(common_kernel__Kernel(tc, ins, outs))
E     File "src/schedule.py:152, in schedule__run
E       n = schedule__half(k, n, free)
E     File "src/schedule.py:80, in schedule__half
E       n = dsdec_cache__latents(k, n, 3, ((6, 7, 0), (5, 4, 0), (6, 7, 1)))
E     File "src/dsdec/cache.py:29, in dsdec_cache__latents
E       return dsdec_cache__copied(k, dsdec_cache__turned(k, n, first, banks), first, banks, n.pe)
E     File "src/dsdec/cache.py:25, in dsdec_cache__copied
E       copy(k.a.latT[first + i][:, 2 * h:2 * h + 2, :].rearrange("p c s -> p (c s)"), k.a.bf(pair[h])).then_inc(sem, 1)
E   Current Instruction Traceback:
E     File "test_sim_stack_loftr_citri_dsdec.py", line 1161, in test_tile_stack_loftr_citri_dsdec
E       _rtest()
E     File "test_sim_stack_loftr_citri_dsdec.py", line 867, in test_tile_stack_loftr_citri_dsdec
E       _ret = tile_stack_loftr_citri_dsdec_kernel(tc, ins, outs)
E     File "src/main.py:9, in tile_stack_loftr_citri_dsdec_kernel
E       schedule__run(common_kernel__Kernel(tc, ins, outs))
E     File "src/schedule.py:152, in schedule__run
E       n = schedule__half(k, n, free)
E     File "src/schedule.py:82, in schedule__half
E       n = citri_up__run(k, n, False, free, citri_down__rows(k, n, before))
E     File "src/citri/up.py:28, in citri_up__run
E       between(o)
E     File "src/citri/down.py:28, in between
E       nc.tensor.matmul(out[i], a.brow[:, i // 4, i % 4 * 128:i % 4 * 128 + 128], a.pat[:], start=i == 0, stop=False, skip_group_check=True)
1 failed
~~~

The wait in taps removed the first pair; the check now names bank 5, the scalar copy of the second pair entry against rows. The vector copies of banks 4 and 7 in that call have the same question. Which banks do sums and squeeze in src/citri/gate.py write, behind which waits?

~~~text
$ cat -n src/citri/gate.py | sed -n '1,56p'
1	from src.citri.config import NEXT, VEC
2	from src.citri.down import BANK, W
3	from src.citri.plan import WEX, WSQ
4	from src.common import exchange, stream
5	from src.common.ops import AF, AX, OP, spread
6	from src.common.gemm import product
7	ROWS, X, SQ = slice(0, 96), slice(96, 120), 120
8	def sums(k, n, mark):
9	    nc, a = k.nc, k.a
10	    y = a.f32(BANK)[:, 0:8 * W].rearrange("p (b j c) -> p b j c", b=8, j=2)
11	    nc.gpsimd.wait_ge(k.pool, n.pool)
12	    nc.gpsimd.tensor_copy(a.e2s[:, X].rearrange("p (b c) -> p b c", b=4), a.y0o[:, :, NEXT]).then_inc(mark, 1)
13	    nc.vector.wait_ge(k.pe, n.pe)
14	    with nc.allow_low_precision(reason="sums of all positions as operands of PE"):
15	        nc.vector.tensor_reduce(a.ysb[:], y[:, :, :, 6], AX.X, OP.add).then_inc(k.dve, 1)
16	    nc.vector.tensor_copy(a.e2s[:, ROWS].rearrange("p (b j c) -> p b j c", b=8, j=2), y[:, :, :, 0:6]).then_inc(mark, 1)
17	    return n._replace(dve=n.dve + 1)
18	def squeeze(k, n, mark):
19	    nc, a = k.nc, k.a
20	    stream.wait(nc.tensor, k, WSQ)
21	    nc.tensor.wait_ge(k.dve, n.dve)
22	    out = a.f32(4)[:, 0:1]
23	    product(k, out, ((a.wsq[:, i, :], a.ysb[:, i:i + 1]) for i in range(8))).then_inc(k.pe, 1)
24	    nc.vector.wait_ge(k.pe, n.pe + 1)
25	    nc.vector.tensor_copy(a.e2s[:, SQ:SQ + 1], out).then_inc(mark, 1)
26	    return n._replace(pe=n.pe + 1)
27	def gather(k):
28	    exchange.broadcast(k.tc, (k.a.e2r[:], k.a.e2s[:], exchange.GATHER))
29	def excite(k, n):
30	    nc, a = k.nc, k.a
31	    nc.vector.tensor_reduce(a.sq[:, 0:1], a.e2r[:, :, SQ], AX.X, OP.add).then_inc(k.dve, 1)
32	    nc.scalar.wait_ge(k.dve, n.dve + 1)
33	    nc.scalar.activation(out=a.sqb[:], in_=a.sq[:, 0:1], func=AF.Relu, scale=1 / 1024, bias=a.vc2[:, VEC["b_sq"]:VEC["b_sq"] + 1]).then_inc(k.act, 1)
34	    parts = a.e2r[:, :, ROWS].rearrange("p (q h) (b j c) -> p h j b q c", h=2, b=8, j=2)
35	    for h in range(2):
36	        out = a.x3f[:].rearrange("p b (q h c) -> p h b q c", q=4, h=2)[:, h]
37	        nc.vector.tensor_tensor(out, parts[:, h, 0], parts[:, 1 - h, 1], OP.add).then_inc(k.dve, 1)
38	    stream.wait(nc.tensor, k, WEX)
39	    nc.tensor.wait_ge(k.act, n.act + 1)
40	    for o in range(8):
41	        ins = nc.tensor.matmul(a.f32(4)[:, o:o + 1], a.wex[:, o * 128:o * 128 + 128], a.sqb[:], start=True, stop=True)
42	    ins.then_inc(k.pe, 1)
43	    nc.vector.wait_ge(k.pe, n.pe + 1)
44	    nc.vector.tensor_tensor(a.gl[:, 1, :], a.f32(4)[:, 0:8], a.vc2[:, VEC["b_ex"]:VEC["b_ex"] + 8], OP.add).then_inc(k.dve, 1)
45	    nc.scalar.wait_ge(k.dve, n.dve + 4)
46	    nc.scalar.activation(out=a.gl[:, 1, :], in_=a.gl[:, 1, :], func=AF.Tanh, scale=0.5).then_inc(k.act, 1)
47	    nc.scalar.preload_act_table_set("natural_log_exp_and_others")
48	    nc.vector.wait_ge(k.act, n.act + 2)
49	    nc.vector.scalar_tensor_tensor(a.gl[:, 2, :], a.gl[:, 1, :], 1.0, a.gl[:, 0, :], OP.add, OP.mult).then_inc(k.dve, 1)
50	    return n._replace(pe=n.pe + 1, act=n.act + 2, dve=n.dve + 5)
51	def forward(k, n):
52	    nc, a = k.nc, k.a
53	    x = a.e2r[:, :, X].rearrange("p r (b c) -> p b r c", b=4)
54	    t = a.x3f[:].rearrange("p b (r c) -> p b r c", r=8)
55	    out = a.x3[:].rearrange("p b (r c) -> p b r c", r=8)
56	    nc.vector.wait_ge(k.dve, n.dve)
~~~

The traceback gives latents at line 80 and up.run at line 82 of the changed src/schedule.py. Does the count handed to rows there equal the act count that latents returned, so that its second scalar copy is that count less one?

~~~text
$ cat -n src/schedule.py | sed -n '74,115p'
74	def half(k, n, free):
75	    with section(k, "pair", "0123", plan2.PAIR, ("gate", 3, "e2s hid2 wup wgate", "4567")):
76	        stream.behind(k, 2)
77	        load3.latent(k)
78	        n = vectors.pad(k, n, k.a.wgate)
79	        n = cache.keys(k, n, 4)
80	        n = cache.latents(k, n, 3, ((6, 7, 0), (5, 4, 0), (6, 7, 1)))
81	        before = n.act
82	        n = up.run(k, n, False, free, down.rows(k, n, before))
83	        n = n._replace(pe=n.pe + 1)
84	        n = gate.sums(k, n, k.mark.gate)
85	        m, act = n, n.act
86	        n = down.partial(k, n, range(1), act)
87	        n = gate.squeeze(k, n, k.mark.gate)
88	        n = down.partial(k, n, range(1, 8), act)
89	        close(k, n, "pair")
90	    return n
91	def third(k, n):
92	    a = k.a
93	    with section(k, "gate", "01234567", plan3.GATE, ("kvs", 1, "kvs"), ("qs", 2, "qs"), ("y1r", 1, "y1r")):
94	        stream.behind(k, 3)
95	        stream.run(k, plan3.WUV, load3.third(k))
96	        n = down.own(k, n, range(6))
97	        n = gate.excite(k, n)
98	        n = w = down.own(k, n, range(6, 8))
99	        n = gate.forward(k, n)
100	        n = f = query3.norm(k, n)
101	        n = h = down.scaled(k, n, w.pe)
102	        n = query3.project(k, n, f, k.mark.kvs)
103	        n = query3.absorb(k, n, k.mark.qs)
104	        k.nc.tensor.wait_ge(k.mark.qs, 2)
105	        n = g = down.gated(k, n, h.act)
106	        n = cache.rotary(k, n, (1, 2, 3))
107	        n = out2.turn(k, n, g.dve, k.mark.y1r)
108	        close(k, n, "gate")
109	    return n
110	def fourth(k, n):
111	    with section(k, "attend", "0123456", plan3.ATTEND, ("mixs", 1, "mixs")):
112	        stream.behind(k, 4)
113	        stream.run(k, plan3.WO, load3.fourth(k))
114	        n = p = scores.pack(k, n)
115	        n = final.blank(k, n)
~~~

src/schedule.py lines 80-82 show that rows receives n.act as latents returned it; gate.py lines 21-23 show squeeze writing bank 4 behind a k.dve wait, and printed lines give sums none by the tensor engine. Does a k.act wait in rows before its first bank 5 matmul clear the named conflict, and what remains?

The message names the scalar copy of bank 5 into latT4 (src/dsdec/cache.py:25) and the first matmul of rows into bank 5 (src/citri/down.py:28). The change gave latents in half three entries, with (5, 4, 0) second, so the scalar engine now reads bank 5. The third entry waits for n.act + 1, the first copy. up.run waits for free[0], a count from dense, and pair.h3; rows at o == 0 waits for WDOWN and bdown. The copy, #75, is one past the #74 the tensor engine knows. Latents returns n.act + 3 and rows gets it as act, so the bank 5 copy is act - 1. The missing wait was not needed before, when the old call drained banks 6 and 7.

~~~diff
--- a/src/citri/down.py
+++ b/src/citri/down.py
@@ -23,6 +23,7 @@
     def between(o):
         if o == 0:
             stream.wait(nc.tensor, k, WDOWN)
+            nc.tensor.wait_ge(k.act, act - 1)
             nc.tensor.wait_ge(k.small.bdown, 16)
             for i in range(8):
                 nc.tensor.matmul(out[i], a.brow[:, i // 4, i % 4 * 128:i % 4 * 128 + 128], a.pat[:], start=i == 0, stop=False, skip_group_check=True)
~~~

The bank 5 conflict goes, since the tensor engine now waits for scalar count act - 1 before rows writes. No cycle arises, because the copy needs no later tensor work. The check then likely passes; the nesting of third in the collective got through the build already.

~~~text
tile_stack_loftr_citri_dsdec.py: 49 modules, 1618 lines
Relative error of output 0 in the simulator: 2.717e-03
Relative error of output 1 in the simulator: 4.004e-03
Relative error of output 2 in the simulator: 4.575e-03
1 passed
~~~

The fix was run again with one part left out at a time (lines of the changed kernel):
- src/citri/down.py:26: needed; without it: E   concourse.bass_interp.WorkerRaceCondition: Worker process crashed during simulation: 2 (exit code 1)
- src/citri/load.py:13: needed; without it: E   concourse.bass_interp.WorkerRaceCondition: Worker process crashed during simulation: 1 (exit code 1), 2 (exit code 1), 3 (exit code 1), 4 (exit code 1), 5 (exit code 1), 6 (exit code 1), 7 (exit c

## Why

In first(), the new latents call has the vector engine read banks 3 and 7 (src/dsdec/cache.py), while taps waited for k.small.taps and k.act, not k.dve; the first run named the later warm matmul against the vector read of bank 3. The wait added in taps covers bank 7 too, but no run named that bank. In half, entry (5, 4, 0) has the scalar engine read bank 5, and rows wrote it with no wait reaching that copy; the second run named this pair. With both waits the check passed; leaving out either brought WorkerRaceCondition back.

The first try slipped by leaving bank 5 open: the tensor engine was synchronized through Activation #74, and the copy was #75.

In these runs, tensor writes to a bank failed where no wait reached another engine's earlier read of it, and held once k.dve and k.act waits covered those reads.

Read before the verdict: src/common/arena.py:1-80, src/schedule.py:12-91, src/common/stream.py:1-70, src/dsdec/cache.py:1-60, src/common/consts.py:1-60, src/citri/load.py:1-45, src/common/sections.py:1-30, src/schedule.py:108-187.
